# Will this change to a Trainium2 kernel pass its check?

The kernel runs 3 model parts in a row (pe, gru, lumina) on the 8 cores of one Trainium2 chip. It is written with Tile and Bass and kept as a source tree under src/, which a build step joins into one file. The check builds it, runs it in the instruction-level simulator with the race detector on, and compares the outputs with a reference. The source before the change passes.

## The change

~~~diff
--- a/src/lumina/attention.py
+++ b/src/lumina/attention.py
@@ -6,7 +6,6 @@
     nc, sb = k.nc, k.sb
     maxima, rows, probs, done = {}, {}, {}, {}
     turns[2].hold(k.pe)
-    k.pe.after(k.act, v)
     for h in range(HEADS):
         ps = sb.bank(BANKS_MAX[h])
         for t in range(TILES):
@@ -24,6 +23,7 @@
             inst = nc.tensor.matmul(ps[:, t * TOKENS : (t + 1) * TOKENS], lhsT=sb.l_ka[:, h, t * P : (t + 1) * P], rhs=sb.l_qa[:, h], start=True, stop=True)
         k.act.after(k.pe, k.pe.mark(inst))
         probs[h] = k.act.mark(nc.scalar.activation(out=sb.l_PT[:, h].rearrange("p t n -> p (t n)"), in_=ps, func=ACT.Exp, scale=SCALE))
+    k.pe.after(k.act, v)
     row(0)
     row(1)
     score(0)
--- a/src/lumina/plan.py
+++ b/src/lumina/plan.py
@@ -67,12 +67,4 @@
     ("l_y", V0 + 29696, (P, 12, 32), BF, "l_down", "end"),
     ("l_yn", V0 + 30464, (32, 1536), BF, "l_down", "end"),
 )
-AFTER_TRUNK = ("l_recv", "l_h2all", "l_rsall", "l_u", "l_bgu", "l_PT", "l_lnr", "l_rl", "l_m2", "l_send", "l_x2", "l_x2b", "l_c", "l_sq2", "l_rstd", "l_h2", "l_hid", "l_sg", "l_y", "l_yn", "g_yT")
-def trunk_use(rows):
-    return [row[0] for row in rows if row[0] not in AFTER_TRUNK]
-HEADS_USE = ("k_mats", "k_minus", "v_cols", "pe_x2", "pe_y0", "g_hT", "g_w_o", "g_b_o", "g_yT", "l_qa", "l_ka", "l_va", "l_m2", "l_PT", "l_lnr", "l_rl", "l_mix", "l_w_o", "l_send", "l_recv")
-END_USE = (
-    "k_mats", "k_eps", "v_cols", "w_dn_last", "pe_hid", "pe_x2", "pe_y0", "pe_y0n", "g_yT", "g_y1", "l_mod", "l_g2", "l_recv", "l_x2", "l_xT", "l_x2b", "l_c",
-    "l_sq2", "l_rstd", "l_h2", "l_h2all", "l_rsall", "l_w_gate", "l_w_up", "l_w_down", "l_sh2", "l_bgu", "l_u", "l_sg", "l_hid", "l_send", "l_y", "l_yn",
-)
 
--- a/src/schedule.py
+++ b/src/schedule.py
@@ -5,7 +5,7 @@
 from src.common.warm import warm
 from src.gru import layer as gru
 from src.gru.output import rows as rows_of
-from src.lumina import enter, fold, plan, project
+from src.lumina import enter, fold, project
 from src.lumina import layer as lumina
 from src.lumina import mlp as mlp_of_lumina
 from src.pe import layer as pe
@@ -17,7 +17,7 @@
     sb = k.sb
     y0, y0_last, y1 = Rows(k, "y0", 10, 768), Rows(k, "y0_last", 10, 256), Rows(k, "y1", 6, 768)
     y2 = [Rows(k, "y2a", 2, 768), Rows(k, "y2b", 2, 768)]
-    with passage(k, "trunk", plan.trunk_use(sb.rows), (), (y0, y1)):
+    with passage(k, "all", [row[0] for row in sb.rows], (y0, y1), (y0_last, *y2)):
         y, entry, angles = pe.run(k)
         angles.spread(k)
         ones, folded, y0_rows = enter.blank(k), fold.Fold(k), mlp.RowsOf(k, y, banks.of("rows0"))
@@ -41,25 +41,20 @@
         k.x.arrived(k.pool, "nall")
         wide_rows, narrow_rows = (0, sb.pe_y0n[:, 0, 0:768], (k.act, wide)), (8, sb.pe_y0n[0:32, 1, 0:768], (k.act, narrow))
         k.x.to_first([y0.pieces(k, wide_rows, narrow_rows), y1.pieces(k, (4, sb.g_y1[0:32, 1], (k.act, last)))])
-        for out in (y0, y1):
-            out.sent(k)
         turns, v = project.run(k, folded, angles.mark, ones, seventh.some)
-    early = gru.Early(k, g)
-    with passage(k, "heads", plan.HEADS_USE):
+        early, shifted = gru.Early(k, g), []
         lumina.weigh_heads(k, turns, v, early, lambda: mlp.output_chunk(k, y, 7, seventh.ps, seventh.mark))
-    shifted = []
-    sixth = mlp.LateChunk(k, 6, banks.of("down_late"), [(k.dve, k.dve.n)])
-    def send_early():
-        free = (k.act, k.act.n), (k.dve, k.dve.n)
-        mark = early.rows()
-        shifted.append(mlp_of_lumina.shift_columns(k, free))
-        sixth.some(16)
-        k.x.arrived(k.pool, "att1")
-        k.x.to_first([y1.pieces(k, (0, sb.g_y1[0:64, 0], mark))])
-    def send_rows(part, rows, *ready):
-        k.x.to_first([y2[part].pieces(k, (0, rows, *ready))])
-        y2[part].sent(k)
-    with passage(k, "end", plan.END_USE, (y0, y1), (y0_last, *y2)):
+        sixth = mlp.LateChunk(k, 6, banks.of("down_late"), [(k.dve, k.dve.n)])
+        def send_early():
+            free = (k.act, k.act.n), (k.dve, k.dve.n)
+            mark = early.rows()
+            shifted.append(mlp_of_lumina.shift_columns(k, free))
+            sixth.some(16)
+            k.x.arrived(k.pool, "att1")
+            k.x.to_first([y1.pieces(k, (0, sb.g_y1[0:64, 0], mark))])
+        def send_rows(part, rows, *ready):
+            k.x.to_first([y2[part].pieces(k, (0, rows, *ready))])
+            y2[part].sent(k)
         x2 = lumina.middle(k, x, send_early, sixth.some)
         mlp.output_chunk(k, y, 6, sixth.ps, sixth.mark)
         wide, narrow = mlp.late_rows(k, y, banks.of("rows0_late"))
~~~

## Review

The diff merges the passages "trunk", "heads" and "end" of src/schedule.py into one passage "all", and moves k.pe.after(k.act, v) in src/lumina/attention.py. What does src/schedule.py do around these passages, and from where does it import passage?

~~~text
$ cat -n src/schedule.py | sed -n '1,75p'
1	from concourse import mybir
2	from src.common import banks, tables
3	from src.common.results import Rows
4	from src.common.sections import passage
5	from src.common.warm import warm
6	from src.gru import layer as gru
7	from src.gru.output import rows as rows_of
8	from src.lumina import enter, fold, plan, project
9	from src.lumina import layer as lumina
10	from src.lumina import mlp as mlp_of_lumina
11	from src.pe import layer as pe
12	from src.pe import mlp
13	def run(k):
14	    with k.tc.manual_schedule(engines={mybir.EngineType.SP}):
15	        stages(k)
16	def stages(k):
17	    sb = k.sb
18	    y0, y0_last, y1 = Rows(k, "y0", 10, 768), Rows(k, "y0_last", 10, 256), Rows(k, "y1", 6, 768)
19	    y2 = [Rows(k, "y2a", 2, 768), Rows(k, "y2b", 2, 768)]
20	    with passage(k, "trunk", plan.trunk_use(sb.rows), (), (y0, y1)):
21	        y, entry, angles = pe.run(k)
22	        angles.spread(k)
23	        ones, folded, y0_rows = enter.blank(k), fold.Fold(k), mlp.RowsOf(k, y, banks.of("rows0"))
24	        weights = lumina.Late(k)
25	        g, late = gru.run(k, entry, weights.beside, folded, angles.make)
26	        x, free = enter.norm_and_send(k, g, late, lambda: y0_rows.turn(range(3)))
27	        weights.behind()
28	        folded.scale()
29	        folded.weights()
30	        last = rows_of(k, sb.l_xT[:, 0:6], (k.dve, x), banks.of("rows1_late"), sb.g_y1[:, 1], k.act)
31	        y0_rows.turn(range(3, 6))
32	        wide, narrow = y0_rows.copy(slice(0, 768))
33	        for line, mark in free:
34	            k.pe.after(line, mark)
35	        project.seed(k, folded, (0,))
36	        seventh = mlp.LateChunk(k, 7, banks.of("down_last"), [(k.act, last)])
37	        seventh.some(20)
38	        k.pe.after(k.act, narrow)
39	        project.seed(k, folded, (1,))
40	        enter.blank_rows(k)
41	        k.x.arrived(k.pool, "nall")
42	        wide_rows, narrow_rows = (0, sb.pe_y0n[:, 0, 0:768], (k.act, wide)), (8, sb.pe_y0n[0:32, 1, 0:768], (k.act, narrow))
43	        k.x.to_first([y0.pieces(k, wide_rows, narrow_rows), y1.pieces(k, (4, sb.g_y1[0:32, 1], (k.act, last)))])
44	        for out in (y0, y1):
45	            out.sent(k)
46	        turns, v = project.run(k, folded, angles.mark, ones, seventh.some)
47	    early = gru.Early(k, g)
48	    with passage(k, "heads", plan.HEADS_USE):
49	        lumina.weigh_heads(k, turns, v, early, lambda: mlp.output_chunk(k, y, 7, seventh.ps, seventh.mark))
50	    shifted = []
51	    sixth = mlp.LateChunk(k, 6, banks.of("down_late"), [(k.dve, k.dve.n)])
52	    def send_early():
53	        free = (k.act, k.act.n), (k.dve, k.dve.n)
54	        mark = early.rows()
55	        shifted.append(mlp_of_lumina.shift_columns(k, free))
56	        sixth.some(16)
57	        k.x.arrived(k.pool, "att1")
58	        k.x.to_first([y1.pieces(k, (0, sb.g_y1[0:64, 0], mark))])
59	    def send_rows(part, rows, *ready):
60	        k.x.to_first([y2[part].pieces(k, (0, rows, *ready))])
61	        y2[part].sent(k)
62	    with passage(k, "end", plan.END_USE, (y0, y1), (y0_last, *y2)):
63	        x2 = lumina.middle(k, x, send_early, sixth.some)
64	        mlp.output_chunk(k, y, 6, sixth.ps, sixth.mark)
65	        wide, narrow = mlp.late_rows(k, y, banks.of("rows0_late"))
66	        warm(k, banks.of("warm_wo2"), 5)
67	        tables.use(k, tables.SILU)
68	        k.x.arrived(k.pool, "h2b")
69	        y0_last.spread(k, (0, sb.pe_y0n[:, 0, 768:1024], (k.act, wide)), (8, sb.pe_y0n[0:32, 1, 768:1024], (k.act, narrow)))
70	        for out in (y0, y1):
71	            out.arrived(k, k.sp)
72	        k.x.arrived(k.sp, "h2b")
73	        mlp_of_lumina.run(k, x2, shifted[0], (k.act, narrow), send_rows)
74	        y0_last.off(k, k.pool)
75	        k.x.departed(k.pool, k.x.so_far())
~~~

src/schedule.py line 4 imports passage from src.common.sections; lines 44-45 call out.sent for y0 and y1, lines 70-71 out.arrived, and the change keeps the second pair and drops the first. What does passage do with the list of tiles and the two tuples?

~~~text
$ cat -n src/common/sections.py | sed -n '1,60p'
1	from contextlib import contextmanager
2	@contextmanager
3	def passage(k, name, uses, rows=(), sends=()):
4	    lines = (k.pe, k.act, k.dve, k.pool) if uses else ()
5	    done = {(r.got, 1): [r.buf[:, :, :]] for r in rows}
6	    if uses:
7	        fin = k.tc.alloc_semaphore(f"fin_{name}")
8	        done[fin, len(lines)] = k.sb.whole(uses)
9	        done |= {(r.out, 1): [r.buf[:, :, :]] for r in sends}
10	    with k.tc.tile_critical(name=name, done=done):
11	        yield
12	        for line in lines:
13	            line.after(line, line.n)
14	            line.e.nop().then_inc(fin, 1)
~~~

The change also drops out.sent of y0 and y1 from src/schedule.py lines 44-45, and line 3 imports Rows from src.common.results. What do sent, arrived, spread and off of Rows do, and which semaphores do they use?

~~~text
$ cat -n src/common/results.py | sed -n '1,75p'
1	from src.common.names import BF, CORES
2	SLOTS = 16
3	class Rows:
4	    def __init__(self, k, name, blocks, width):
5	        self.name, self.keys, self.by_owner = name, [], False
6	        self.buf = k.nc.dram_tensor(f"rows_{name}", [blocks, CORES, SLOTS, width], BF)
7	        self.got, self.out = (k.tc.alloc_semaphore(f"{word}_{name}") for word in ("got", "out"))
8	    def pieces(self, k, *pieces):
9	        key, parts = f"{self.name}_{len(self.keys)}", []
10	        for at, src, *marks in pieces:
11	            for pair in marks:
12	                k.pool.after(*pair)
13	            blocks = self.buf[at : at + src.shape[0] // SLOTS]
14	            parts.append(([blocks[:, rank] for rank in range(CORES)], src))
15	        self.keys.append(key)
16	        return key, parts
17	    def sent(self, k):
18	        k.nc.gpsimd.nop().then_inc(self.out, 1)
19	    def spread(self, k, *pieces):
20	        for i, (at, src, (line, mark)) in enumerate(pieces):
21	            key, n = f"{self.name}_{i}", src.shape[0]
22	            k.pool.after(line, mark)
23	            dst = self.buf[:, :, :, :].rearrange("i c b d -> (i c b) d").rearrange("(c r) d -> c r d", c=CORES)
24	            k.x.send(key, dst[:, at * SLOTS : at * SLOTS + n], src, apart=True, repeat="R p f -> S R p f")
25	            self.keys.append(key)
26	        self.by_owner = True
27	        self.sent(k)
28	    def off(self, k, line):
29	        for key in self.keys:
30	            k.x.off(line, key)
31	    def arrived(self, k, line):
32	        for key in self.keys:
33	            k.x.arrived(line, key)
34	        line.e.clobber_nop([line.e.lower_ap(self.buf[:, :, :, :])])
35	        line.e.nop().then_inc(self.got, 1)
36	    def store(self, k, out, cols=slice(None), queues=()):
37	        rows, queues = self.buf[:, :, :, :].rearrange("i c b d -> (i c b) d"), queues or (k.nc.sync,)
38	        if self.by_owner:
39	            dst, src = out[:, cols].rearrange("(i c b) d -> c b i d", c=CORES, b=SLOTS), rows.rearrange("(c i b) d -> c b i d", c=CORES, b=SLOTS)
40	            parts = [(dst[c], src[c]) for c in range(CORES)]
41	        else:
42	            dst, src = (ap.rearrange("(r b) d -> b r d", b=SLOTS) for ap in (out[:, cols], rows))
43	            each = src.shape[1] // len(queues)
44	            parts = [(dst[:, at : at + each], src[:, at : at + each]) for at in range(0, src.shape[1], each)]
45	        for i, (out_part, part) in enumerate(parts):
46	            queues[i % len(queues)].dma_start(out=out_part, in_=part, cond=k.pid < 1)
~~~

src/common/sections.py lines 3-14 open a tile_critical whose done map ties tiles to a semaphore fin, and src/common/results.py lines 17-18 show sent increments out while 32-35 show arrived increments got. Which other places in src use passage, tile_critical, trunk_use, the lists of plan, sb.whole or Tile's slots?

~~~text
$ grep -rnE 'passage\(|tile_critical|manual_schedule|_USE|trunk_use|AFTER_TRUNK|plan\.|whole|\.rows\b|tile_pool|\.tile\(|from_tile|\.k = |dma_start|Kernel|clobber_nop' src
src/main.py:20:        self.sb = Arena(tc.nc, [*consts.ROWS, *vectors.ROWS, *pe_plan.ROWS, *gru_plan.ROWS, *lumina_plan.ROWS])
src/pe/first.py:20:            norm.rows(self.k, self.n, t)
src/pe/norm.py:7:        self.stats, self.roots, self.rows, self.turned, self.copied = {}, {}, {}, {}, {}
src/pe/norm.py:27:    s.rows[t] = k.dve.mark(
src/pe/norm.py:34:    k.pe.after(k.dve, s.rows[t])
src/pe/output.py:8:        self.k = k
src/pe/attention.py:18:        self.rows, self.scored, self.weighed, self.divided, self.turned, self.kept = {}, {}, {}, {}, {}, {}
src/pe/attention.py:44:        s.rows[job] = k.act, softmax.max_rows(k, m, marks[0], tiles, s.narrow, sb.pe_qa[64:65, h, t0 : t0 + n], k.act)
src/pe/attention.py:54:        k.pe.after(*s.rows[job])
src/gru/layer.py:27:        k.pe.after(k.act, fold.rows)
src/gru/layer.py:49:        return k.act, output.rows(k, k.sb.g_yT[:, :, :], (k.act, self.kept), banks.of("rows1_early"), k.sb.g_y1[:, 0], k.act)
src/schedule.py:14:    with k.tc.manual_schedule(engines={mybir.EngineType.SP}):
src/schedule.py:20:    with passage(k, "trunk", plan.trunk_use(sb.rows), (), (y0, y1)):
src/schedule.py:48:    with passage(k, "heads", plan.HEADS_USE):
src/schedule.py:54:        mark = early.rows()
src/schedule.py:62:    with passage(k, "end", plan.END_USE, (y0, y1), (y0_last, *y2)):
src/schedule.py:78:    with passage(k, "wide", (), (y0_last,)):
src/schedule.py:81:    with passage(k, "first", (), y2[:1]):
src/schedule.py:84:    with passage(k, "last", (), y2[1:]):
src/common/arena.py:18:        self.rows = list(rows)
src/common/arena.py:19:        for i, a in enumerate(self.rows):
src/common/arena.py:21:            for b in self.rows[:i]:
src/common/arena.py:23:        self._whole = {}
src/common/arena.py:24:        for name, at, shape, dtype, _, _ in self.rows:
src/common/arena.py:25:            self._whole[name] = nc.alloc_sbuf_tensor_at(name, list(shape), dtype, offset=FIRST + at)
src/common/arena.py:26:            setattr(self, name, self._whole[name])
src/common/arena.py:28:    def whole(self, names):
src/common/arena.py:29:        shapes = {name: shape for name, _, shape, _, _, _ in self.rows}
src/common/arena.py:30:        return [*(self._whole[n][tuple(slice(None) for _ in shapes[n])] for n in names), self._psum[:, :]]
src/common/sections.py:3:def passage(k, name, uses, rows=(), sends=()):
src/common/sections.py:8:        done[fin, len(lines)] = k.sb.whole(uses)
src/common/sections.py:10:    with k.tc.tile_critical(name=name, done=done):
src/common/lines.py:23:        engine.dma_start(out=out, in_=in_).then_inc(self.sem, 16)
src/common/stream.py:14:        self.sp.e.dma_start(out=out, in_=in_).then_inc(self.sems[lane], 16)
src/common/results.py:34:        line.e.clobber_nop([line.e.lower_ap(self.buf[:, :, :, :])])
src/common/results.py:46:            queues[i % len(queues)].dma_start(out=out_part, in_=part, cond=k.pid < 1)
src/lumina/plan.py:70:AFTER_TRUNK = ("l_recv", "l_h2all", "l_rsall", "l_u", "l_bgu", "l_PT", "l_lnr", "l_rl", "l_m2", "l_send", "l_x2", "l_x2b", "l_c", "l_sq2", "l_rstd", "l_h2", "l_hid", "l_sg", "l_y", "l_yn", "g_yT")
src/lumina/plan.py:71:def trunk_use(rows):
src/lumina/plan.py:72:    return [row[0] for row in rows if row[0] not in AFTER_TRUNK]
src/lumina/plan.py:73:HEADS_USE = ("k_mats", "k_minus", "v_cols", "pe_x2", "pe_y0", "g_hT", "g_w_o", "g_b_o", "g_yT", "l_qa", "l_ka", "l_va", "l_m2", "l_PT", "l_lnr", "l_rl", "l_mix", "l_w_o", "l_send", "l_recv")
(44 lines in all)
~~~

The grep shows all sb rows placed at fixed offsets by src/common/arena.py and six passages, of which the change merges the first three; no pool tiles are matched. The ends of trunk and heads gave PE, ACT, DVE and Pool each a nop on fin_trunk and fin_heads, likely a barrier. Hazards: an access across the old trunk or heads end that lost its wait; PSUM bank reuse; l_va, l_m2 and l_PT; and the got and out counts. From the hunk: what does src/lumina/attention.py wait for?

~~~text
$ cat -n src/lumina/attention.py | sed -n '1,75p'
1	from src.common import banks, softmax
2	from src.common.names import ACT, AXIS, P
3	from src.lumina.config import HEADS, SCALE, TILES, TOKENS
4	BANKS_MAX, BANKS_ROW, BANKS_SCORE, BANKS_OUT = (banks.of(n) for n in ("l_max", "l_row", "l_score", "l_out"))
5	def run(k, turns, v, beside, idle, spare):
6	    nc, sb = k.nc, k.sb
7	    maxima, rows, probs, done = {}, {}, {}, {}
8	    turns[2].hold(k.pe)
9	    k.pe.after(k.act, v)
10	    for h in range(HEADS):
11	        ps = sb.bank(BANKS_MAX[h])
12	        for t in range(TILES):
13	            inst = nc.tensor.matmul(ps[:, t * TOKENS : (t + 1) * TOKENS], lhsT=sb.l_qa[:, h, t * P : (t + 1) * P], rhs=sb.l_ka[:, h], start=True, stop=True)
14	        k.dve.after(k.pe, k.pe.mark(inst))
15	        maxima[h] = k.dve.mark(nc.vector.reduce_max(out=sb.l_m2[:, 2 * h : 2 * h + 2], in_=ps.rearrange("p (t n) -> p t n", t=TILES), axis=AXIS.X))
16	    ring = softmax.Pass(BANKS_ROW)
17	    def row(h):
18	        copier = (k.act, k.act, k.dve)[h]
19	        rows[h] = copier, softmax.max_rows(k, sb.l_m2[:, 2 * h : 2 * h + 2], maxima[h], TILES, ring, sb.l_qa[64:65, h], copier)
20	    def score(h):
21	        ps = sb.bank(BANKS_SCORE[h])
22	        k.pe.after(*rows[h])
23	        for t in range(TILES):
24	            inst = nc.tensor.matmul(ps[:, t * TOKENS : (t + 1) * TOKENS], lhsT=sb.l_ka[:, h, t * P : (t + 1) * P], rhs=sb.l_qa[:, h], start=True, stop=True)
25	        k.act.after(k.pe, k.pe.mark(inst))
26	        probs[h] = k.act.mark(nc.scalar.activation(out=sb.l_PT[:, h].rearrange("p t n -> p (t n)"), in_=ps, func=ACT.Exp, scale=SCALE))
27	    row(0)
28	    row(1)
29	    score(0)
30	    row(2)
31	    spare()
32	    spared = k.dve.n
33	    score(1)
34	    score(2)
35	    for h in range(HEADS):
36	        k.pe.after(k.dve, spared if h == HEADS - 1 else maxima[h])
37	        beside(h)
38	        for t in range(TILES):
39	            done[h] = softmax.value_unit(k, sb.bank(BANKS_OUT[h])[:, 0:TOKENS], sb.l_va[:, t, h], sb.l_PT[:, h, t], probs[h], t == 0, t == TILES - 1)
40	    idle()
41	    mixed = {}
42	    for group in ((0, 1), (2,)):
43	        slot = group[0] // 2
44	        for h in group:
45	            mine, sums = softmax.halves(h == 1)
46	            k.act.after(k.pe, done[h])
47	            inst = softmax.log(k, sb.l_lnr[mine, slot], sb.bank(BANKS_OUT[h])[sums, 0:TOKENS])
48	        k.act.chain(inst)
49	        rows = slice(0, 64 * len(group))
50	        k.dve.after(k.act, k.act.mark(softmax.inverse(k, sb.l_rl[rows, slot], sb.l_lnr[rows, slot])))
51	        for h in group:
52	            mine = softmax.halves(h == 1)[0]
53	            k.dve.after(k.pe, done[h])
54	            mixed[h] = k.dve.mark(nc.vector.tensor_mul(sb.l_mix[mine, h // 2], sb.bank(BANKS_OUT[h])[mine, 0:TOKENS], sb.l_rl[mine, slot]))
55	    return mixed
~~~

The same hunk raises the question of where the tiles of these phases lie: which rows of src/lumina/plan.py start at V0 or other regions, with which first and last stages?

~~~text
$ grep -rnE '^    \("|^[A-Z0-9_, ]+ = ' src/lumina/plan.py
3:W0 = 68608
4:V0 = 4096
5:L0, L1 = A0, A0 + 29184 + 18048
6:ROWS = (
7:    ("l_w_qkv", W0, (P, 12, 576), BF, "down", "l_qkv"),
8:    ("l_w_o", W0 + 13824, (P, 2, 1536), BF, "down", "l_wo"),
9:    ("l_w_mod", W_DN, (P, 12, 1152), BF, "start", "qkv"),
10:    ("l_w_gate", W0 + 47616, (P, 12, 512), BF, "gru", "l_ff"),
11:    ("l_w_up", W0 + 59904, (P, 12, 512), BF, "gru", "l_ff"),
12:    ("l_w_down", W0 + 72192, (P, 4, 1536), BF, "gru", "l_down"),
13:    ("l_silu", 3264, (P, 12), BF, "start", "wo"),
14:    ("l_modown", 3296, (P, 9), F32, "start", "gru"),
15:    ("l_mod", 3360, (P, 8, 9), F32, "start", "end"),
16:    ("l_g1", 3648, (P, 12), F32, "start", "end"),
17:    ("l_g2", 3712, (P, 12), F32, "start", "end"),
18:    ("l_th", 3776, (P, 12), F32, "start", "gru"),
19:    ("l_c0", 3872, (P, 12), F32, "start", "gru"),
20:    ("l_nT", L0 + 25856, (P, 6, 32), BF, "l_in", "l_in"),
21:    ("l_cx", L0 + 26240, (P, 6, 32), F32, "l_in", "l_in"),
22:    ("l_sqx", L0 + 27008, (P, 6, 32), BF, "l_in", "l_in"),
23:    ("l_rx", L0 + 27392, (P, 2, 32), F32, "l_in", "l_in"),
24:    ("l_nall", L0 + 7680, (P, 8, 6, 32), BF, "up", "l_qkv"),
25:    ("l_sh", 3936, (P, 12), BF, "start", "end"),
26:    ("l_brow", W0 + 22272, (P, 576), BF, "gru", "l_qkv"),
27:    ("l_f0", L0 + 5120, (P, 576), F32, "gru", "l_in"),
28:    ("l_f1", L0 + 10752, (P, 576), F32, "gru", "l_in"),
29:    ("l_f2", L0 + 13056, (P, 576), F32, "gru", "l_in"),
30:    ("l_f3", L0 + 15360, (P, 576), F32, "gru", "l_in"),
31:    ("l_f4", L0 + 52480, (P, 576), F32, "gru", "l_in"),
32:    ("l_f5", W0 + 19968, (P, 576), F32, "gru", "l_in"),
33:    ("l_xT", L1, (P, 12, 32), BF, "l_in", "l_wo"),
34:    ("l_angx", W0 + 84480, (P, 8, 2, 32, 2), BF, "gru", "l_in"),
35:    ("l_angn", L0 + 7424, (P, 2, 2, 32), BF, "up", "l_in"),
36:    ("l_cosT", W0 + 86784, (P, 256), BF, "gru", "l_qkv"),
37:    ("l_sinT", W0 + 87296, (P, 256), BF, "gru", "l_qkv"),
38:    ("l_recv", V0, (P, 8, 384), BF, "l_in", "l_down"),
39:    ("l_h2all", V0 + 6144, (P, 8, 12, 32), BF, "l_in", "l_ff"),
40:    ("l_sq", V0 + 18432, (P, 3, 256), BF, "l_qkv", "l_qkv"),
41:    ("l_rs", V0 + 19968, (P, 3, 256), F32, "l_qkv", "l_qkv"),
42:    ("l_ln", V0 + 23040, (P, 3, 256), F32, "l_qkv", "l_qkv"),
(69 lines in all)
~~~

src/lumina/attention.py lines 8-13 show that the wait on v stood ahead of the max matmuls on the BANKS_MAX banks, which read l_qa and l_ka; after the change turns[2].hold stands alone there. What do turns and v from project.run cover, and on which banks and engines were the last writes of l_qa, l_ka and l_va made?

~~~text
$ cat -n src/lumina/project.py | sed -n '1,80p'
1	from src.common import banks, consts, norm, rope, vectors
2	from src.common.names import ACT, ALU, P
3	from src.lumina.config import EPS, TOKENS, XC
4	BANKS, BANKS_MEAN, BANKS_V = banks.of("pack"), banks.of("mean"), banks.of("l_v")
5	def packs(k):
6	    sb, low, high = k.sb, slice(0, 64), slice(64, 128)
7	    return (
8	        ("lumina_gq", [(low, sb.l_qa[0:64, 0], k.act), (high, sb.l_qa[0:64, 1], k.act)]),
9	        ("lumina_gqk", [(low, sb.l_qa[0:64, 2], k.act), (high, sb.l_ka[0:64, 0], k.act)]),
10	        ("lumina_gk", [(low, sb.l_ka[0:64, 1], k.act), (high, sb.l_ka[0:64, 2], k.dve)]),
11	    )
12	def seed(k, fold, tiles):
13	    for i in range(3) if 0 in tiles else ():
14	        fold.seed(k.sb.bank(BANKS[i])[:, 0:TOKENS], i * P, P, True)
15	    for t in tiles:
16	        fold.seed(k.sb.bank(BANKS_V[t])[:, 0:192], 384, 192, False)
17	def product(k, i, fold):
18	    nc, sb = k.nc, k.sb
19	    ps = sb.bank(BANKS[i])[:, 0:TOKENS]
20	    for c in range(XC):
21	        k.pe.after(k.dve, fold.folded[0, c])
22	        inst = nc.tensor.matmul(ps, lhsT=sb.l_w_qkv[:, c, i * P : (i + 1) * P], rhs=sb.l_nall[:, :, c], start=False, stop=(c == XC - 1), skip_group_check=True)
23	    raw = k.pe.mark(inst)
24	    k.act.after(k.pe, raw)
25	    return raw, k.act.mark(nc.scalar.activation(out=sb.l_sq[:, i], in_=ps, func=ACT.Square))
26	def head_norm(k, i, raw, square, gain):
27	    nc, sb = k.nc, k.sb
28	    ms = sb.bank(BANKS_MEAN[i % 2])[:, 0:TOKENS]
29	    k.pe.after(k.act, square)
30	    mean = k.pe.mark(nc.tensor.matmul(ms, lhsT=sb.k_head[:, :], rhs=sb.l_sq[:, i], start=True, stop=True))
31	    m = norm.root(k, BANKS_MEAN[i % 2], TOKENS, mean, 1, consts.eps(k, EPS), sb.l_ln[:, i], sb.l_rs[:, i])
32	    k.dve.after(k.pe, raw)
33	    k.dve.after(k.act, m)
34	    return k.dve.mark(nc.vector.scalar_tensor_tensor(out=sb.l_qg[:, i], in0=sb.bank(BANKS[i])[:, 0:TOKENS], scalar=vectors.col(k, gain), in1=sb.l_rs[:, i], op0=ALU.mult, op1=ALU.mult))
35	def values(k, fold, t):
36	    nc, sb = k.nc, k.sb
37	    ps = sb.bank(BANKS_V[t])[:, 0:192]
38	    for c in range(XC):
39	        k.pe.after(k.dve, fold.folded[1, c])
40	        for i in range(4):
41	            rows = ps[32 * i : 32 * i + 32]
42	            inst = nc.tensor.matmul(rows, lhsT=sb.l_nall[:, 4 * t + i, c], rhs=sb.l_w_qkv[:, c, 384:576], start=False, stop=(c == XC - 1), skip_group_check=True)
43	    return k.pe.mark(inst)
44	def keep_values(k, t, mark):
45	    nc, sb = k.nc, k.sb
46	    ps = sb.bank(BANKS_V[t])[:, 0:192]
47	    k.act.after(k.pe, mark)
48	    for head in range(3):
49	        at = 64 * (head % 2)
50	        inst = nc.scalar.copy(sb.l_va[:, t, head, at : at + 64], ps[:, 64 * head : 64 * head + 64])
51	    return k.act.mark(inst)
52	def turn(k, i, mark):
53	    return rope.add(k, mark, BANKS[i], TOKENS, k.sb.l_t1[:, i], k.sb.l_t2[:, i], packs(k)[i][1])
54	def angled(k, i, normed):
55	    sb = k.sb
56	    return rope.products(k, sb.l_qg[:, i], (k.dve, normed), sb.l_cosT[:, :], sb.l_sinT[:, :], sb.l_t1[:, i], sb.l_t2[:, i], None)
57	def run(k, fold, tables, ones, fill):
58	    gains = [gain for gain, _ in packs(k)]
59	    k.dve.after(k.act, tables)
60	    k.act.after(k.pool, ones)
61	    k.x.arrived(k.pe, "nall")
62	    raws, squares, marks, turns = {}, {}, {}, {}
63	    for i in range(2):
64	        raws[i], squares[i] = product(k, i, fold)
65	    marks[0] = angled(k, 0, head_norm(k, 0, raws[0], squares[0], gains[0]))
66	    raws[2], squares[2] = product(k, 2, fold)
67	    marks[1] = angled(k, 1, head_norm(k, 1, raws[1], squares[1], gains[1]))
68	    v0 = values(k, fold, 0)
69	    marks[2] = angled(k, 2, head_norm(k, 2, raws[2], squares[2], gains[2]))
70	    v1 = values(k, fold, 1)
71	    turns[0] = turn(k, 0, marks[0])
72	    turns[1] = turn(k, 1, marks[1])
73	    keep_values(k, 0, v0)
74	    fill(6)
75	    turns[2] = turn(k, 2, marks[2])
76	    fill(6)
77	    return turns, keep_values(k, 1, v1)
~~~

The bank names l_max, l_row, l_score and l_out come from src.common.banks in src/lumina/attention.py line 4. Which physical PSUM banks do they name, and which other users share those banks around the end of the trunk?

~~~text
$ cat -n src/common/banks.py | sed -n '1,80p'
1	from src.common.stages import STAGES
2	ROWS = (
3	    ("tile", (0, 1), "start", "qkv", ()),
4	    ("q", (2,), "start", "qkv", ()),
5	    ("k", (3,), "start", "qkv", ()),
6	    ("pair", (4, 5), "start", "qkv", ()),
7	    ("v", (6,), "start", "qkv", ()),
8	    ("spare", (7,), "start", "qkv", ()),
9	    ("max", (0, 1, 2), "att", "att", ()),
10	    ("max_first", (1, 2, 3, 4), "att", "att", ("max",)),
11	    ("score", (3, 4, 5), "att", "att", ("max_first",)),
12	    ("out", (6, 7), "att", "att", ()),
13	    ("own", (1, 2), "att", "att", ("max", "max_first")),
14	    ("wo0", (0,), "att", "att", ("max",)),
15	    ("norm0", (1, 2), "att", "att", ("max", "max_first", "own")),
16	    ("wo1", (0,), "wo", "wo", ()),
17	    ("norm1", (1, 2), "wo", "wo", ()),
18	    ("up0", (3, 4, 0, 1), "wo", "up", ("wo1", "norm1")),
19	    ("wo2", (5,), "wo", "wo", ()),
20	    ("norm2", (6, 7), "wo", "wo", ()),
21	    ("up", (2, 5, 6, 7), "up", "up", ()),
22	    ("down", (0, 1, 2, 3), "down", "down", ()),
23	    ("rows0", (4, 7), "gru_out", "gru_out", ()),
24	    ("gate_rx", (0, 1), "gru", "gru", ()),
25	    ("gate_z", (2, 3), "gru", "gru", ()),
26	    ("gate_h", (4,), "gru", "gru", ()),
27	    ("state", (5, 6), "down", "gru", ()),
28	    ("warm_gru", (7,), "gru", "gru", ()),
29	    ("shift", (7, 3), "gru", "gru", ("gate_z", "warm_gru")),
30	    ("angles", (1,), "gru", "gru", ("gate_rx",)),
31	    ("late", (1, 3), "gru", "gru_out", ("gate_rx", "gate_z", "shift", "angles")),
32	    ("norm_x", (0, 2), "gru_out", "l_in", ()),
33	    ("rows1_late", (5,), "gru_out", "l_in", ()),
34	    ("down_last", (5,), "l_in", "l_qkv", ("rows1_late",)),
35	    ("warm_in", (3,), "l_in", "l_in", ()),
36	    ("pack", (0, 1, 2), "l_qkv", "l_qkv", ()),
37	    ("mean", (3, 4), "l_qkv", "l_qkv", ()),
38	    ("l_v", (6, 7), "l_qkv", "l_qkv", ()),
39	    ("l_score", (0, 1, 2), "l_att", "l_att", ()),
40	    ("l_max", (3, 4, 6), "l_att", "l_att", ()),
41	    ("l_out", (3, 4, 5), "l_att", "l_att", ("l_max",)),
42	    ("l_row", (7, 2), "l_att", "l_att", ("l_score",)),
43	    ("warm_att", (7,), "l_att", "l_att", ("l_row",)),
44	    ("early", (7,), "l_att", "l_att", ("l_row", "warm_att")),
45	    ("part", (0, 1, 2, 6), "l_wo", "l_wo", ()),
46	    ("sum", (7, 0), "l_wo", "l_wo", ("part",)),
47	    ("rows1_early", (2,), "l_wo", "l_wo", ("part",)),
48	    ("l_norm", (3, 4), "l_wo", "l_wo", ()),
49	    ("down_late", (5,), "l_wo", "l_wo", ()),
50	    ("shift2", (6,), "l_wo", "l_wo", ("part",)),
51	    ("warm_wo2", (6,), "l_wo", "l_wo", ("part", "shift2")),
52	    ("rows0_late", (7,), "l_wo", "l_wo", ("sum",)),
53	    ("gate", (0, 2, 3, 5), "l_ff", "l_ff", ()),
54	    ("gated", (1, 6, 4, 7), "l_ff", "l_ff", ()),
55	    ("part2", (0, 1, 2, 6), "l_down", "l_down", ()),
56	    ("sum2", (3, 4), "l_down", "l_down", ()),
57	    ("rows2", (5, 7, 0, 1), "l_down", "l_down", ("part2",)),
58	)
59	def checked(rows):
60	    stage, table = STAGES.index, {}
61	    for i, (name, banks, first, last, _) in enumerate(rows):
62	        for other, others, a, b, _ in rows[:i]:
63	            meet = stage(first) <= stage(b) and stage(a) <= stage(last) and set(banks) & set(others)
64	            assert not meet or other in rows[i][4], (other, name)
65	        table[name] = banks
66	    return table
67	TABLE = checked(ROWS)
68	def of(name):
69	    banks = TABLE[name]
70	    return banks[0] if len(banks) == 1 else banks
~~~

project.py lines 74-77 put v after turns[2]; banks.py lines 38 and 42 give l_v banks 6, 7 and l_row banks 7, 2, so the moved wait still stands ahead of row(0) on bank 7. Line 40 of banks.py puts the third max on bank 6, which project.py line 50 reads on ACT. Still open are the tiles across the removed passage ends; which bytes of lumina's plan are shared?

~~~text
$ cat -n src/lumina/plan.py | sed -n '38,78p'
38	    ("l_recv", V0, (P, 8, 384), BF, "l_in", "l_down"),
39	    ("l_h2all", V0 + 6144, (P, 8, 12, 32), BF, "l_in", "l_ff"),
40	    ("l_sq", V0 + 18432, (P, 3, 256), BF, "l_qkv", "l_qkv"),
41	    ("l_rs", V0 + 19968, (P, 3, 256), F32, "l_qkv", "l_qkv"),
42	    ("l_ln", V0 + 23040, (P, 3, 256), F32, "l_qkv", "l_qkv"),
43	    ("l_qg", V0 + 26112, (P, 3, 256), BF, "l_qkv", "l_qkv"),
44	    ("l_t1", V0 + 27648, (P, 3, 256), BF, "l_qkv", "l_qkv"),
45	    ("l_t2", V0 + 29184, (P, 3, 256), BF, "l_qkv", "l_qkv"),
46	    ("l_qa", W_DN + 19456, (P, 3, 256), BF, "gru", "l_att"),
47	    ("l_ka", W_DN + 20992, (P, 3, 256), BF, "gru", "l_att"),
48	    ("l_va", W_DN + 22528, (P, 2, 3, 128), BF, "gru", "l_att"),
49	    ("l_PT", V0 + 35328, (P, 3, 2, 256), BF, "l_att", "l_att"),
50	    ("l_lnr", V0 + 38400, (P, 2, 256), F32, "l_att", "l_att"),
51	    ("l_rl", V0 + 40448, (P, 2, 256), F32, "l_att", "l_att"),
52	    ("l_m2", V0 + 42496, (P, 6), BF, "l_att", "l_att"),
53	    ("l_mix", V0 + 42528, (P, 2, 256), BF, "l_in", "l_wo"),
54	    ("l_send", V0 + 43552, (P, 8, 12, 32), BF, "l_wo", "l_down"),
55	    ("l_x2", V0 + 18432, (P, 12, 32), F32, "l_wo", "l_down"),
56	    ("l_x2b", V0 + 19968, (P, 12, 32), BF, "l_wo", "l_wo"),
57	    ("l_c", V0 + 20736, (P, 12, 32), F32, "l_wo", "l_wo"),
58	    ("l_sq2", V0 + 22272, (P, 12, 32), BF, "l_wo", "l_wo"),
59	    ("l_rstd", V0 + 23040, (P, 2, 32), F32, "l_wo", "l_wo"),
60	    ("l_rsall", V0 + 33536, (P, 8, 32), F32, "l_in", "l_ff"),
61	    ("l_u", V0 + 19968, (P, 2, 256), F32, "l_ff", "l_ff"),
62	    ("l_sh2", 1312, (P, 12), BF, "start", "end"),
63	    ("l_bgu", 1280, (P, 8), F32, "start", "end"),
64	    ("l_h2", V0 + 23296, (P, 12, 32), BF, "l_wo", "l_wo"),
65	    ("l_hid", V0 + 24064, (P, 4, 256), BF, "l_ff", "l_down"),
66	    ("l_sg", V0 + 26112, (P, 2, 256), F32, "l_ff", "l_ff"),
67	    ("l_y", V0 + 29696, (P, 12, 32), BF, "l_down", "end"),
68	    ("l_yn", V0 + 30464, (32, 1536), BF, "l_down", "end"),
69	)
70	AFTER_TRUNK = ("l_recv", "l_h2all", "l_rsall", "l_u", "l_bgu", "l_PT", "l_lnr", "l_rl", "l_m2", "l_send", "l_x2", "l_x2b", "l_c", "l_sq2", "l_rstd", "l_h2", "l_hid", "l_sg", "l_y", "l_yn", "g_yT")
71	def trunk_use(rows):
72	    return [row[0] for row in rows if row[0] not in AFTER_TRUNK]
73	HEADS_USE = ("k_mats", "k_minus", "v_cols", "pe_x2", "pe_y0", "g_hT", "g_w_o", "g_b_o", "g_yT", "l_qa", "l_ka", "l_va", "l_m2", "l_PT", "l_lnr", "l_rl", "l_mix", "l_w_o", "l_send", "l_recv")
74	END_USE = (
75	    "k_mats", "k_eps", "v_cols", "w_dn_last", "pe_hid", "pe_x2", "pe_y0", "pe_y0n", "g_yT", "g_y1", "l_mod", "l_g2", "l_recv", "l_x2", "l_xT", "l_x2b", "l_c",
76	    "l_sq2", "l_rstd", "l_h2", "l_h2all", "l_rsall", "l_w_gate", "l_w_up", "l_w_down", "l_sh2", "l_bgu", "l_u", "l_sg", "l_hid", "l_send", "l_y", "l_yn",
77	)
~~~

For the same passage ends, src/lumina/attention.py lines 41-55 leave mixed on DVE and schedule.py line 40 calls enter.blank_rows before nall. Where in src are l_mix, l_send, l_recv, l_PT, l_xT, g_yT, the blanks and Turn.hold written, read or waited for?

~~~text
$ grep -rnE 'sb\.(l_mix|l_send|l_recv|l_PT|l_xT|l_x2|g_yT|l_c|l_sq2)\b|memset|memzero|def (hold|blank|blank_rows|middle|weigh_heads|value_unit)|\.hold\(' src
src/pe/first.py:7:def blank(k, i):
src/pe/first.py:12:    return k.pool.chain(k.nc.gpsimd.memset(part, value))
src/pe/first.py:23:    def blank(self, *parts):
src/pe/layer.py:42:        k.sp.after(k.pool, k.pool.mark(nc.gpsimd.memset(sb.pe_xo[:, 1], 0.0)))
src/pe/project.py:78:        before.hold(k.pe)
src/pe/attention.py:61:def hold(k, s, job):
src/pe/attention.py:108:        p.turns[0, which].hold(k.pe)
src/pe/attention.py:114:        p.turns[i, 1].hold(k.pe)
src/gru/layer.py:46:        self.kept = k.act.mark(k.nc.scalar.copy(k.sb.g_yT[:, :, :], self.part.banks[0]))
src/gru/layer.py:49:        return k.act, output.rows(k, k.sb.g_yT[:, :, :], (k.act, self.kept), banks.of("rows1_early"), k.sb.g_y1[:, 0], k.act)
src/gru/state.py:31:def blank(k):
src/gru/state.py:32:    return k.pool.chain(k.nc.gpsimd.memset(k.sb.g_hT[:, :, :, :], 0.0))
src/schedule.py:30:        last = rows_of(k, sb.l_xT[:, 0:6], (k.dve, x), banks.of("rows1_late"), sb.g_y1[:, 1], k.act)
src/common/consts.py:26:    nc.gpsimd.memset(sb.k_neghalf[:, :], -0.5)
src/common/consts.py:27:    nc.gpsimd.memset(sb.k_32th[:, :], 1 / 32)
src/common/consts.py:29:        inst = nc.gpsimd.memset(sb.k_eps[:, i : i + 1], eps)
src/common/rope.py:32:    def hold(self, line):
src/common/softmax.py:45:def value_unit(k, out, values, probs, probs_mark, first, last):
src/lumina/reduce.py:7:    dst, src = k.sb.l_send[:, :, m], ps.rearrange("p (s t) -> p s t", t=OWN)
src/lumina/reduce.py:17:            dst = k.sb.l_recv[:, :, :].rearrange("p r (m t) -> p r m t", t=OWN)[:, :, chunks].rearrange("p r m t -> p r (m t)")
src/lumina/reduce.py:18:            k.x.scatter(f"{key}{i}", dst, k.sb.l_send[:, :, chunks].rearrange("p s m t -> p s (m t)"), (k.pool, behind))
src/lumina/reduce.py:24:        inst = k.nc.tensor.matmul(ps, lhsT=k.sb.k_ident[:, :], rhs=k.sb.l_recv[:, r, cols], start=(r == 0), stop=(r == 7))
src/lumina/output.py:18:        return nc.tensor.matmul(banks_of(m), lhsT=w, rhs=sb.l_mix[:, chunk], start=chunk == 0, stop=chunk == 1)
src/lumina/output.py:33:        x2 = sb.l_x2[:, chunks]
src/lumina/output.py:35:        rounded = k.dve.mark(nc.vector.tensor_add(sb.l_x2b[:, chunks], x2, sb.l_xT[:, chunks]))
src/lumina/output.py:36:        x2_mark = k.dve.mark(nc.vector.tensor_add(x2, x2, sb.l_xT[:, chunks]))
src/lumina/output.py:44:        k, x2_mark, sb.l_x2[:, :, :], total, sb.l_c[:, :, :], sb.l_sq2[:, :, :], sb.l_rstd[:, 1], sb.l_rstd[:, 0], KC, OWN, WIDTH,
src/lumina/layer.py:22:def weigh_heads(k, turns, v, early, spare):
src/lumina/layer.py:26:def middle(k, x, idle, fill):
src/lumina/mlp.py:86:            k.pe.after(k.dve, k.dve.mark(nc.vector.scalar_tensor_tensor(out=y, in0=sums[:, m - chunks.start], scalar=gate, in1=sb.l_x2[:, m], op0=ALU.mult, op1=ALU.add)))
src/lumina/enter.py:13:        x = k.dve.mark(nc.vector.tensor_copy(sb.l_xT[:, chunks], late.banks[i]))
src/lumina/enter.py:14:        parts += [(sb.l_xT[:, c], k.dve, x) for c in range(3 * i, 3 * i + 3)]
src/lumina/enter.py:20:    centred = k.dve.mark(nc.vector.scalar_tensor_tensor(out=sb.l_cx[:, :, :], in0=mean, scalar=-1.0 / GRU_WIDTH, in1=sb.l_xT[:, 0:XC], op0=ALU.mult, op1=ALU.add))
src/lumina/enter.py:31:    k.pool.mark(nc.gpsimd.tensor_copy(sb.l_xT[:, XC:], sb.l_xT[:, 0:XC]))
src/lumina/enter.py:44:def blank_rows(k):
src/lumina/enter.py:46:    k.pool.mark(k.nc.gpsimd.memset(k.sb.l_mix[64:128, 1], 0.0))
src/lumina/enter.py:47:def blank(k):
src/lumina/enter.py:51:    nc.gpsimd.memset(sb.l_qa[64:128, :, :], 0.0)
src/lumina/enter.py:52:    k.pool.chain(nc.gpsimd.memset(sb.l_ka[64:128, :, :], 1.0))
src/lumina/enter.py:53:    k.pool.chain(nc.gpsimd.memset(sb.l_va[:, :, :, :], 1.0))
(45 lines in all)
~~~

The grep shows Pool memsets l_mix[64:128, 1] at src/lumina/enter.py:46 and copies l_xT[:, XC:] at line 31, both with marks not kept there; readers are src/lumina/output.py:18, 35 and 36. In attention.py line 54 DVE writes l_mix[mine]. The printed plan rows put l_PT, l_lnr, l_rl, l_m2 at V0+35328 to 42508 clear of those V0 rows. Which line does the reader at line 18 wait for?

~~~text
$ cat -n src/lumina/output.py | sed -n '1,50p'
1	from src.common import banks, consts, norm
2	from src.common.names import P
3	from src.common.warm import warm
4	from src.lumina import mod, reduce
5	from src.lumina.config import EPS, GATE_A, KC, OWN, PARTS, TOKENS, WIDTH
6	BANKS, BANKS_SUM, BANKS_NORM, BANK_SPARE = (banks.of(n) for n in ("part", "sum", "l_norm", "warm_wo2"))
7	def partials(k, mixed):
8	    nc, sb = k.nc, k.sb
9	    spreads, banks_of = [], lambda m: sb.bank(BANKS[m % 4])[:, 0:TOKENS]
10	    for i in range(2):
11	        k.stream.wait(k.pe, f"l_w_o{i}")
12	    def product(m, chunk):
13	        if m >= 4 and chunk == 0:
14	            k.pe.after(*spreads[m - 4])
15	        for h in ((0, 1), (2,))[chunk]:
16	            k.pe.after(k.dve, mixed[h])
17	        w = sb.l_w_o[:, chunk, m * P : (m + 1) * P]
18	        return nc.tensor.matmul(banks_of(m), lhsT=w, rhs=sb.l_mix[:, chunk], start=chunk == 0, stop=chunk == 1)
19	    for m in range(4):
20	        product(m, 0)
21	    for m in range(KC):
22	        if m >= 4:
23	            product(m, 0)
24	        mark = k.pe.mark(product(m, 1))
25	        spreads.append(reduce.spread(k, m, banks_of(m), mark))
26	        reduce.send(k, "att", spreads, "nall")
27	def finish(k, x_mark, idle, fill):
28	    nc, sb = k.nc, k.sb
29	    idle()
30	    parts = []
31	    k.dve.after(k.dve, x_mark)
32	    for part, chunks in enumerate(PARTS):
33	        x2 = sb.l_x2[:, chunks]
34	        reduce.gated(k, "att", part, BANKS_SUM[part], GATE_A, x2)
35	        rounded = k.dve.mark(nc.vector.tensor_add(sb.l_x2b[:, chunks], x2, sb.l_xT[:, chunks]))
36	        x2_mark = k.dve.mark(nc.vector.tensor_add(x2, x2, sb.l_xT[:, chunks]))
37	        parts += [(sb.l_x2b[:, m], k.dve, rounded) for m in range(chunks.start, chunks.stop)]
38	    total = norm.sums(k, parts, BANKS_NORM[0], OWN)
39	    def gather(part, mark):
40	        chunks = PARTS[part]
41	        k.pool.after(k.dve, mark)
42	        k.x.gather(f"h2{'ab'[part]}", sb.l_h2all[:, :, chunks].rearrange("p r c t -> p r (c t)"), sb.l_h2[:, chunks].rearrange("p c t -> p (c t)"), (k.pool, "att1"))
43	    steps = norm.split_norm(
44	        k, x2_mark, sb.l_x2[:, :, :], total, sb.l_c[:, :, :], sb.l_sq2[:, :, :], sb.l_rstd[:, 1], sb.l_rstd[:, 0], KC, OWN, WIDTH,
45	        consts.eps(k, EPS), BANKS_NORM, sb.l_h2[:, :, :], sb.l_g2[:, :], PARTS, gather,
46	    )
47	    next(steps)
48	    warm(k, BANK_SPARE, 3)
49	    k.pool.after(k.act, norm.finish(steps))
50	    k.x.gather("root", sb.l_rsall[:, :, :], sb.l_rstd[:, 0])
~~~

The two Pool writes at src/lumina/enter.py lines 31 and 46 need a path to the readers on PE and DVE. What surrounds them, and does any later wait on Pool or its chain reach those marks, for instance through the nall send?

~~~text
$ cat -n src/lumina/enter.py | sed -n '1,56p'
1	from src.common import banks, consts, norm, rope
2	from src.common.lines import Batch
3	from src.common.names import ACT, ALU, P
4	from src.lumina import load
5	from src.lumina.config import EPS, GRU_WIDTH, OWN, XC
6	BANK_ANGLES, BANKS_NORM = banks.of("angles"), banks.of("norm_x")
7	def norm_and_send(k, g, late, idle):
8	    nc, sb = k.nc, k.sb
9	    parts, n = [], OWN
10	    for i in range(2):
11	        chunks = slice(3 * i, 3 * i + 3)
12	        k.dve.after(k.pe, late.add(g, i))
13	        x = k.dve.mark(nc.vector.tensor_copy(sb.l_xT[:, chunks], late.banks[i]))
14	        parts += [(sb.l_xT[:, c], k.dve, x) for c in range(3 * i, 3 * i + 3)]
15	    row = lambda ap: ap.unsqueeze(1).broadcast_to([P, XC, n])
16	    k.dve.after(k.pe, norm.sums(k, parts, BANKS_NORM[0], n))
17	    k.dve.after(k.dve, x)
18	    idle()
19	    mean = row(sb.bank(BANKS_NORM[0])[:, 0:n])
20	    centred = k.dve.mark(nc.vector.scalar_tensor_tensor(out=sb.l_cx[:, :, :], in0=mean, scalar=-1.0 / GRU_WIDTH, in1=sb.l_xT[:, 0:XC], op0=ALU.mult, op1=ALU.add))
21	    k.act.after(k.dve, centred)
22	    squared = k.act.mark(nc.scalar.activation(out=sb.l_sqx[:, :, :], in_=sb.l_cx[:, :, :], func=ACT.Square))
23	    total = norm.sums(k, [(sb.l_sqx[:, c], k.act, squared) for c in range(XC)], BANKS_NORM[1], n)
24	    root = norm.root(k, BANKS_NORM[1], n, total, GRU_WIDTH, consts.eps(k, EPS), sb.l_rx[:, 1], sb.l_rx[:, 0])
25	    k.dve.after(k.act, root)
26	    k.dve.after(k.dve, centred)
27	    normed = k.dve.mark(nc.vector.tensor_mul(sb.l_nT[:, :, :], sb.l_cx[:, :, :], row(sb.l_rx[:, 0])))
28	    k.pool.after(k.dve, normed)
29	    k.pool.after(k.pool, k.pool.n)
30	    k.pool.after(k.dve, x)
31	    k.pool.mark(nc.gpsimd.tensor_copy(sb.l_xT[:, XC:], sb.l_xT[:, 0:XC]))
32	    k.x.gather("nall", sb.l_nall[:, :, :, :].rearrange("p r c t -> p r (c t)"), sb.l_nT[:, :, :].rearrange("p c t -> p (c t)"), (k.pool, "mod"), apart=True)
33	    return x, ((k.act, root), (k.dve, normed))
34	def load_angles(k):
35	    batch = Batch(k.tc, "l_angles")
36	    load.angles(k, batch)
37	    return batch
38	def spread_angles(k, batch):
39	    sb = k.sb
40	    batch.done(k.pool)
41	    k.pool.after(k.pe, k.down_done)
42	    angles = rope.Tables(sb.l_angx, BANK_ANGLES)
43	    return angles.spread(k, [(sb.l_angn[:, i], out[:, :].rearrange("p (c s b) -> p s c b", s=2, b=16)) for i, out in enumerate((sb.l_cosT, sb.l_sinT))])
44	def blank_rows(k):
45	    k.pool.after(k.pool, k.pool.n)
46	    k.pool.mark(k.nc.gpsimd.memset(k.sb.l_mix[64:128, 1], 0.0))
47	def blank(k):
48	    nc, sb = k.nc, k.sb
49	    k.pool.after(k.pe, k.down_done)
50	    k.pool.after(k.pool, k.pool.n)
51	    nc.gpsimd.memset(sb.l_qa[64:128, :, :], 0.0)
52	    k.pool.chain(nc.gpsimd.memset(sb.l_ka[64:128, :, :], 1.0))
53	    k.pool.chain(nc.gpsimd.memset(sb.l_va[:, :, :, :], 1.0))
54	    return k.pool.mark(nc.gpsimd.memset(sb.l_w_o[64:128, 1], 0.0))
~~~

output.py lines 15-18 show PE waiting for mixed on DVE, and enter.py lines 44-46 show the Pool memset of l_mix[64:128, 1] whose mark blank_rows does not return. The wait of project.py line 60 takes ones, the earlier mark of enter.py line 54. The path from l_xT's copy, and lines of Early, Turn.hold and the exchange, were not read. Does the check report the l_mix pair?

## Verdict

1. The change joins passages trunk, heads and end, drops sent for y0 and y1, and moves the wait on v behind the max matmuls.
2. Before, src/common/sections.py lines 12-14 drained PE, ACT, DVE and Pool into fin_trunk; the next passage likely waited for it. Now that drain stands once, at the end.
3. Moved wait: bank 7, l_row's first (banks.py:42), is still behind v. Bank 6 is read by keep_values(0), which stands on ACT before turns[2] (project.py:73-75). This closes only if hold waits for turns[2]'s ACT mark; hold was not read, likely closed.
4. Results: y0 and y1 keep arrived, which increments got once (results.py:35; schedule.py:70-71). Tile's handling of done was not read; likely harmless.
5. l_mix: Pool zeroes l_mix[64:128, 1] (enter.py:46), after the nall gather was issued (schedule.py:26, 40). PE reads l_mix[:, 1] at output.py:18, behind mixed[2] on DVE (line 16) and l_w_o. DVE's write of mixed waits for ACT and PE (attention.py:50-54). PE's nall wait (project.py:61) concerns a gather issued before the memset; ones is an earlier mark. No line read orders the memset before PE's read; the trunk's end likely did. It weighs most and likely fires.
6. l_xT[:, XC:], copied by Pool (enter.py:31) and read by DVE (output.py:35-36), stands open as well; the exchange may order it.
7. Early's lines, unread, could still hold a Pool wait. The outcome is likely a data race on l_mix.

Forecast: data race.

## The check

~~~text
tile_stack_pe_gru_lumina.py: 47 modules, 2419 lines
E   concourse.bass_interp.WorkerRaceCondition: Worker process crashed during simulation: 1 (exit code 1), 2 (exit code 1), 3 (exit code 1), 4 (exit code 1), 5 (exit code 1), 6 (exit code 1), 7 (exit code 1), 8 (exit code 1)
E   Worker 1 raised bass_rust.RaceCondition: Single-core race (core 0)
E   READ(timed_kernel/l_mix_221) without proper synchronization with prior op WRITE(timed_kernel/l_mix_221) which is Pool instruction #84, but this READ is only synchronized with Pool instructions through #82.
E   Prior Instruction I-4219 :  PL Memset wait:S[line_pool]>=61 out=[dt.bfloat16@timed_kernel/l_mix_221_set+33024:[[512, 64], [1, 256]]] mode=Const constant=0  update:S[line_pool]++1 layer=timed_kernel
E   Current Instruction I-5253 :  PE Matmult wait:S[line_dve]>=212 out=[dt.float32@psum_banks_set:[[4096, 128], [1, 256]]] in=[dt.bfloat16@timed_kernel/l_mix_221_set+256:[[512, 128], [1, 256]], dt.bfloat16@timed_kernel/l_w_o_176_set+1536:[[3072, 128], [1, 128]]] start_tensor_calc=False stop_tensor_calc=True tile_size=(128, 128) tile_position=(0, 0)  update:S[line_pe]++1 layer=timed_kernel
E   Prior WRITE AP: PhysicalAccessPattern(ap=[[512, 64], [1, 256]], offset=33024, dtype=dt.bfloat16, dynamic_ap_info=None, memref='timed_kernel/l_mix_221', memsetref='timed_kernel/l_mix_221_set', shape_register=None, bass_ap=None)
E   Current READ AP: PhysicalAccessPattern(ap=[[512, 128], [1, 256]], offset=256, dtype=dt.bfloat16, dynamic_ap_info=None, memref='timed_kernel/l_mix_221', memsetref='timed_kernel/l_mix_221_set', shape_register=None, bass_ap=None)
E   Shadow view of prior WRITE:2162
E   Shadow view of current READ:2433
E   Prior Instruction Traceback:
E     File "test_sim_stack_pe_gru_lumina.py", line 1161, in test_tile_stack_pe_gru_lumina
E       _rtest()
E     File "test_sim_stack_pe_gru_lumina.py", line 867, in test_tile_stack_pe_gru_lumina
E       _ret = tile_stack_pe_gru_lumina_kernel(tc, ins, outs)
E     File "src/main.py:35, in tile_stack_pe_gru_lumina_kernel
E       schedule__run(k)
E     File "src/schedule.py:15, in schedule__run
E       schedule__stages(k)
E     File "src/schedule.py:40, in schedule__stages
E       lumina_enter__blank_rows(k)
E     File "src/lumina/enter.py:46, in lumina_enter__blank_rows
E       k.pool.mark(k.nc.gpsimd.memset(k.sb.l_mix[64:128, 1], 0.0))
E   Current Instruction Traceback:
E     File "test_sim_stack_pe_gru_lumina.py", line 1161, in test_tile_stack_pe_gru_lumina
E       _rtest()
E     File "test_sim_stack_pe_gru_lumina.py", line 867, in test_tile_stack_pe_gru_lumina
E       _ret = tile_stack_pe_gru_lumina_kernel(tc, ins, outs)
E     File "src/main.py:35, in tile_stack_pe_gru_lumina_kernel
E       schedule__run(k)
E     File "src/schedule.py:15, in schedule__run
E       schedule__stages(k)
E     File "src/schedule.py:46, in schedule__stages
E       lumina_layer__weigh_heads(k, turns, v, early, lambda: pe_mlp__output_chunk(k, y, 7, seventh.ps, seventh.mark))
E     File "src/lumina/layer.py:25, in lumina_layer__weigh_heads
E       lumina_output__partials(k, mixed)
E     File "src/lumina/output.py:24, in lumina_output__partials
E       mark = k.pe.mark(product(m, 1))
E     File "src/lumina/output.py:18, in product
E       return nc.tensor.matmul(banks_of(m), lhsT=w, rhs=sb.l_mix[:, chunk], start=chunk == 0, stop=chunk == 1)
E   caused by RuntimeError: in instruction I-5253: OpDebugInfo(OpDebugInfoData { op_name: None, tensorizer_id: None, filename: Some("tile_stack_pe_gru_lumina.py"), lineno: Some(1214), bass_funcname: Some("lumina_output__partials.<locals>.product"), kernel_name: Some("test_tile_stack_pe_gru_lumina:timed_kernel"), 
E   (The other workers' errors are in this exception's `raised`, and on stderr.)
1 failed
~~~

## Finding the cause

The check names the l_mix pair: Pool memset #84 of src/lumina/enter.py:46 against the PE matmul of src/lumina/output.py:18, PE being ordered through Pool #82. A repair can use a mark returned by blank_rows. What do mark, after and chain return and count in src/common/lines.py?

~~~text
$ cat -n src/common/lines.py | sed -n '1,75p'
1	class Line:
2	    def __init__(self, tc, engine, name):
3	        self.e, self.name = engine, name
4	        self.sem = tc.alloc_semaphore(f"line_{name}")
5	        self.n = 0
6	        self.seen = {}
7	    def mark(self, inst):
8	        inst.then_inc(self.sem, 1)
9	        self.n += 1
10	        return self.n
11	    def chain(self, inst):
12	        value = self.mark(inst)
13	        self.after(self, value)
14	        return value
15	    def after(self, line, value):
16	        if value and self.seen.get(line.name, 0) < value:
17	            self.e.wait_ge(line.sem, value)
18	            self.seen[line.name] = value
19	class Batch:
20	    def __init__(self, tc, name):
21	        self.name, self.sem, self.n = name, tc.alloc_semaphore(f"batch_{name}"), 0
22	    def load(self, engine, out, in_):
23	        engine.dma_start(out=out, in_=in_).then_inc(self.sem, 16)
24	        self.n += 16
25	        return self
26	    def done(self, line):
27	        if line.seen.get(self.name, 0) < self.n:
28	            line.e.wait_ge(self.sem, self.n)
29	            line.seen[self.name] = self.n
~~~

The other pair left open is the copy of l_xT[:, XC:] at src/lumina/enter.py:31 against src/lumina/output.py:35-36. Which lines of src wait for Pool on another engine, or issue Pool work whose mark could be dropped?

~~~text
$ grep -rnE 'after\(k\.pool|k\.pool|gpsimd' src
src/main.py:16:        self.pool, self.sp = Line(tc, nc.gpsimd, "pool"), Line(tc, nc.sync, "sp")
src/pe/first.py:11:    k.pool.after(k.pool, k.pool.n)
src/pe/first.py:12:    return k.pool.chain(k.nc.gpsimd.memset(part, value))
src/pe/first.py:52:        self.loads.angles[min(i, 1)].done(self.k.pool)
src/pe/first.py:61:        self.p.silu = mod.condition(k, (k.pool, k.cols))
src/pe/first.py:153:        k.pe.after(k.pool, k.cols)
src/pe/norm.py:19:    k.pool.after(k.dve, s.stats[t])
src/pe/norm.py:20:    k.pool.chain(nc.gpsimd.tensor_scalar_add(rs, sb.v_mv[:, slot, 1:2], EPS))
src/pe/norm.py:21:    s.roots[t] = k.pool.mark(consts.inverse_root(k, rs, 1))
src/pe/norm.py:24:    k.dve.after(k.pool, s.roots[t])
src/pe/output.py:21:            k.dve.after(k.pool, k.cols)
src/pe/layer.py:41:        k.pool.after(k.dve, projected.turns[2, 0].raw)
src/pe/layer.py:42:        k.sp.after(k.pool, k.pool.mark(nc.gpsimd.memset(sb.pe_xo[:, 1], 0.0)))
src/pe/mlp.py:48:    k.pool.after(k.dve, mark)
src/pe/mlp.py:50:    k.x2_moved = k.pool.mark(k.nc.gpsimd.tensor_add(k.sb.pe_x2[:, :, cols], k.sb.pe_x2e[:, :, cols], bias))
src/pe/mlp.py:61:    k.dve.after(k.pool, k.x2_moved)
src/pe/attention.py:104:        k.pool.after(*pair)
src/pe/attention.py:109:    k.pe.after(k.pool, p.blank)
src/gru/layer.py:10:            k.stream.pieces(key, parts, [(k.pe, mark), (k.pool, k.x2_moved), (k.dve, k.x2_read)])
src/gru/layer.py:14:        k.pool.after(line, mark)
src/gru/state.py:28:    k.act.after(k.pool, blank)
src/gru/state.py:29:    k.dve.after(k.pool, blank)
src/gru/state.py:32:    return k.pool.chain(k.nc.gpsimd.memset(k.sb.g_hT[:, :, :, :], 0.0))
src/gru/load.py:16:    batch.load(nc.gpsimd, sb.g_b_in[:, :], ins["gru_b_in"][:].rearrange("(r n) -> r n", r=1))
src/gru/load.py:17:    batch.load(nc.gpsimd, sb.g_b_o[:, :], ins["gru_b_o"][:].rearrange("(r n) -> r n", r=1))
src/gru/load.py:21:            batch.load(nc.gpsimd, sb.g_hb[at : at + 16, :], ins["gru_h0"][:, EACH * j : EACH * (j + 1)])
src/schedule.py:41:        k.x.arrived(k.pool, "nall")
src/schedule.py:53:            k.x.arrived(k.pool, "att1")
src/schedule.py:63:        k.x.arrived(k.pool, "h2b")
src/schedule.py:69:        y0_last.off(k, k.pool)
src/schedule.py:70:        k.x.departed(k.pool, k.x.so_far())
src/common/norm.py:42:        k.pool.after(self.line, self.squared)
src/common/norm.py:43:        self.gained = k.pool.chain(nc.gpsimd.tensor_mul(self.c, self.c, self.wide(gain)))
src/common/norm.py:49:        k.dve.after(k.pool, self.gained)
src/common/sections.py:4:    lines = (k.pe, k.act, k.dve, k.pool) if uses else ()
src/common/results.py:12:                k.pool.after(*pair)
src/common/results.py:18:        k.nc.gpsimd.nop().then_inc(self.out, 1)
src/common/results.py:22:            k.pool.after(line, mark)
src/common/consts.py:26:    nc.gpsimd.memset(sb.k_neghalf[:, :], -0.5)
src/common/consts.py:27:    nc.gpsimd.memset(sb.k_32th[:, :], 1 / 32)
(84 lines in all)
~~~

The traceback runs through src/lumina/layer.py:25 inside weigh_heads. What other work and waits does weigh_heads hold?

~~~text
$ cat -n src/lumina/layer.py | sed -n '1,40p'
1	from src.lumina import attention, enter, load, output
2	def prefetch_early(k):
3	    for key, out, in_ in load.output_weights(k):
4	        k.stream.push(key, out, in_, [(k.pe, k.up_done[7])])
5	class Late:
6	    def __init__(self, k):
7	        self.k, self.free, self.loads = k, [(k.pe, k.down_done)], load.mlp_weights(k)
8	    def beside(self):
9	        for key, pieces in self.loads[:2]:
10	            self.k.stream.pieces(key, pieces, self.free, 4)
11	    def behind(self):
12	        self.k.x.off(self.k.sp, "nall")
13	        for key, pieces in self.loads[2:]:
14	            self.k.stream.pieces(key, pieces, self.free, 4)
15	class Angles:
16	    def __init__(self, k):
17	        self.batch, self.mark = enter.load_angles(k), None
18	    def spread(self, k):
19	        self.turn = enter.spread_angles(k, self.batch)
20	    def make(self):
21	        self.mark = self.turn()
22	def weigh_heads(k, turns, v, early, spare):
23	    mixed = attention.run(k, turns, v, early.seed, early.make, spare)
24	    early.keep()
25	    output.partials(k, mixed)
26	def middle(k, x, idle, fill):
27	    return output.finish(k, x, idle, fill)
~~~

gru.Early(k, g) is called in src/schedule.py between the old passages and its rows method writes g_y1. Which tiles does it read and write, and behind which marks?

~~~text
$ cat -n src/gru/layer.py | sed -n '1,60p'
1	from src.common import banks, tables
2	from src.common.lines import Batch
3	from src.common.warm import warm
4	from src.gru import load, output, state, steps
5	def prefetch(k, between):
6	    up, first = k.up_done, load.input_weights(k)
7	    between = [(key, [(out, in_)]) for key, out, in_ in between]
8	    for items, mark in ((first[:3], k.wo_done), (first[3:], up[0]), (load.recurrent_weights(k), up[3]), (between, up[7]), (load.output_weights(k), up[7])):
9	        for key, parts in items:
10	            k.stream.pieces(key, parts, [(k.pe, mark), (k.pool, k.x2_moved), (k.dve, k.x2_read)])
11	def small_loads(k, free):
12	    batch = Batch(k.tc, "gru_small")
13	    for line, mark in free:
14	        k.pool.after(line, mark)
15	    load.small(k, batch)
16	    return batch
17	class Entry:
18	    def __init__(self, k, small):
19	        self.k, self.g, self.small, self.blank = k, steps.Steps(), small, state.blank(k)
20	    def chunk(self, c, mark):
21	        if c == 0:
22	            state.first(self.k, self.g, self.small, self.blank)
23	        self.last = mark
24	def run(k, entry, start, fold, angles):
25	    g, late = entry.g, output.Output(k, 2, 1, banks.of("late"))
26	    def seed():
27	        k.pe.after(k.act, fold.rows)
28	        warm(k, banks.of("warm_gru"), 2)
29	        late.seed()
30	    def beside(parts):
31	        return lambda: [part() for part in parts]
32	    fills = {3: (fold.scale, fold.scale), 4: (fold.scale, fold.scale), 5: (fold.scale, fold.keep_shift)}
33	    steps.run(k, g, entry.last, {0: start, 4: beside((angles, fold.shift)), 5: seed}, fills)
34	    tables.use(k, tables.ATTENTION)
35	    return g, late
36	class Early:
37	    def __init__(self, k, g):
38	        self.k, self.g, self.part = k, g, output.Output(k, 0, 2, (banks.of("early"),))
39	    def seed(self, i):
40	        self.part.seed((i,))
41	    def make(self):
42	        self.made = self.part.add(self.g, 0)
43	    def keep(self):
44	        k = self.k
45	        k.act.after(k.pe, self.made)
46	        self.kept = k.act.mark(k.nc.scalar.copy(k.sb.g_yT[:, :, :], self.part.banks[0]))
47	    def rows(self):
48	        k = self.k
49	        return k.act, output.rows(k, k.sb.g_yT[:, :, :], (k.act, self.kept), banks.of("rows1_early"), k.sb.g_y1[:, 0], k.act)
~~~

src/common/lines.py lines 7-18 show mark returning the count of the semaphore and after waiting for it; layer.py and gru/layer.py show no Pool wait in their printed heads code. The memset waits for Pool's earlier marks (enter.py:45), so its mark covers the copy of enter.py:31 too. Does one PE wait before the heads cure the pair?

The message names a read of l_mix by the PE matmul of src/lumina/output.py:18 that is not ordered behind the Pool memset of src/lumina/enter.py:46 (Pool #84, PE synchronized through #82). blank_rows marks the memset but does not return the mark; partials waits for the streams of l_w_o, and product for mixed on DVE and, from m = 4 on, for the spread of m - 4. Before the change the end of passage trunk, where PE, ACT, DVE and Pool incremented fin_trunk (src/common/sections.py:12-14), likely stood between the memset and the heads. The hunk of src/schedule.py that folds trunk, heads and end into the one passage "all" removed it. The copy of l_xT[:, XC:], which output.py:35-36 reads, bears an earlier Pool mark than the memset.

~~~diff
--- a/src/lumina/enter.py
+++ b/src/lumina/enter.py
@@ -43,7 +43,7 @@
     return angles.spread(k, [(sb.l_angn[:, i], out[:, :].rearrange("p (c s b) -> p s c b", s=2, b=16)) for i, out in enumerate((sb.l_cosT, sb.l_sinT))])
 def blank_rows(k):
     k.pool.after(k.pool, k.pool.n)
-    k.pool.mark(k.nc.gpsimd.memset(k.sb.l_mix[64:128, 1], 0.0))
+    return k.pool.mark(k.nc.gpsimd.memset(k.sb.l_mix[64:128, 1], 0.0))
 def blank(k):
     nc, sb = k.nc, k.sb
     k.pool.after(k.pe, k.down_done)
--- a/src/schedule.py
+++ b/src/schedule.py
@@ -37,12 +37,13 @@
         seventh.some(20)
         k.pe.after(k.act, narrow)
         project.seed(k, folded, (1,))
-        enter.blank_rows(k)
+        blanked = enter.blank_rows(k)
         k.x.arrived(k.pool, "nall")
         wide_rows, narrow_rows = (0, sb.pe_y0n[:, 0, 0:768], (k.act, wide)), (8, sb.pe_y0n[0:32, 1, 0:768], (k.act, narrow))
         k.x.to_first([y0.pieces(k, wide_rows, narrow_rows), y1.pieces(k, (4, sb.g_y1[0:32, 1], (k.act, last)))])
         turns, v = project.run(k, folded, angles.mark, ones, seventh.some)
         early, shifted = gru.Early(k, g), []
+        k.pe.after(k.pool, blanked)
         lumina.weigh_heads(k, turns, v, early, lambda: mlp.output_chunk(k, y, 7, seventh.ps, seventh.mark))
         sixth = mlp.LateChunk(k, 6, banks.of("down_late"), [(k.dve, k.dve.n)])
         def send_early():
~~~

The l_mix race should go away, and the copy of l_xT reaches DVE through PE's marks of the max matmuls. The check likely passes; another access that the removed passage ends ordered could still be reported.

~~~text
tile_stack_pe_gru_lumina.py: 47 modules, 2420 lines
E   concourse.bass_interp.WorkerRaceCondition: Worker process crashed during simulation: 1 (exit code 1), 2 (exit code 1), 3 (exit code 1), 4 (exit code 1), 5 (exit code 1), 6 (exit code 1), 7 (exit code 1), 8 (exit code 1)
E   Worker 1 raised bass_rust.PsumBankConflict: PSUM bank conflict (core 0): Activation READ(psum_banks) and the earlier PE WRITE(psum_banks) both use PSUM bank 2, partitions 0-31, and nothing orders them: the earlier instruction is PE instruction #2648 and engine Activation is only synchronized with PE instructions through #2645. Two engines may not access one 2048-byte PSUM bank within the same 32-partition quadrant at the same time, reads included and whether or not their bytes overlap (here partitions 0-63 on PE and 0-127 on Activation): the bank is one single-ported RAM per partition and the hardware does not arbitrate. On trn2 the NEFF runs to completion and NRT reports TRAINIUM_NC_ERROR_TYPE_PSUM_COLLISION (NRT_EXEC_COMPLETED_WITH_ERR, code 1004), a colliding read can return corrupted data and a colliding Activation or DVE write is mostly dropped; measured for every pairing of a PE write, an Activation read or write and a DVE read or write in one block, clean across quadrants and across banks. Order the two with a semaphore wait, or put them on different banks. (neuron-cc's sc
E   Prior Instruction I-5312 :  PE Matmult out=[dt.bfloat16@psum_banks_set+2048:[[8192, 64], [1, 128]]] in=[dt.bfloat16@timed_kernel/k_mats_94_set:[[512, 128], [1, 128]], dt.bfloat16@timed_kernel/g_yT_174_set:[[384, 128], [1, 64]]] start_tensor_calc=True stop_tensor_calc=True is_transpose=True tile_size=(128, 64) tile_position=(0, 0)  layer=timed_kernel
E   Current Instruction I-5303 : ACT TensorCopy wait:S[line_pe]>=330 out=[dt.bfloat16@timed_kernel/l_send_222_set+320:[[3072, 128], [384, 8], [1, 32]]] in=[dt.float32@psum_banks_set+1024:[[4096, 128], [1, 256]]]  update:S[line_act]++1 layer=timed_kernel
E   Prior WRITE AP: PhysicalAccessPattern(ap=[[8192, 64], [1, 128]], offset=2048, dtype=dt.bfloat16, dynamic_ap_info=None, memref='psum_banks', memsetref='psum_banks_set', shape_register=None, bass_ap=None)
E   Current READ AP: PhysicalAccessPattern(ap=[[4096, 128], [1, 256]], offset=1024, dtype=dt.float32, dynamic_ap_info=None, memref='psum_banks', memsetref='psum_banks_set', shape_register=None, bass_ap=None)
E   Prior Instruction Traceback:
E     File "test_sim_stack_pe_gru_lumina.py", line 1161, in test_tile_stack_pe_gru_lumina
E       _rtest()
E     File "test_sim_stack_pe_gru_lumina.py", line 867, in test_tile_stack_pe_gru_lumina
E       _ret = tile_stack_pe_gru_lumina_kernel(tc, ins, outs)
E     File "src/main.py:35, in tile_stack_pe_gru_lumina_kernel
E       schedule__run(k)
E     File "src/schedule.py:15, in schedule__run
E       schedule__stages(k)
E     File "src/schedule.py:59, in schedule__stages
E       x2 = lumina_layer__middle(k, x, send_early, sixth.some)
E     File "src/lumina/layer.py:27, in lumina_layer__middle
E       return lumina_output__finish(k, x, idle, fill)
E     File "src/lumina/output.py:29, in lumina_output__finish
E       idle()
E     File "src/schedule.py:51, in send_early
E       mark = early.rows()
E     File "src/gru/layer.py:49, in rows
E       return k.act, gru_output__rows(k, k.sb.g_yT[:, :, :], (k.act, self.kept), common_banks__of("rows1_early"), k.sb.g_y1[:, 0], k.act)
E     File "src/gru/output.py:41, in gru_output__rows
E       inst = k.nc.tensor.transpose(ps[:, m * common_names__P : (m + 1) * common_names__P], x[:, m], k.sb.k_ident[:, :])
E   Current Instruction Traceback:
E     File "test_sim_stack_pe_gru_lumina.py", line 1161, in test_tile_stack_pe_gru_lumina
E       _rtest()
E     File "test_sim_stack_pe_gru_lumina.py", line 867, in test_tile_stack_pe_gru_lumina
E       _ret = tile_stack_pe_gru_lumina_kernel(tc, ins, outs)
E     File "src/main.py:35, in tile_stack_pe_gru_lumina_kernel
E       schedule__run(k)
E     File "src/schedule.py:15, in schedule__run
E       schedule__stages(k)
E     File "src/schedule.py:47, in schedule__stages
E       lumina_layer__weigh_heads(k, turns, v, early, lambda: pe_mlp__output_chunk(k, y, 7, seventh.ps, seventh.mark))
E     File "src/lumina/layer.py:25, in lumina_layer__weigh_heads
E       lumina_output__partials(k, mixed)
...
E       spreads.append(lumina_reduce__spread(k, m, banks_of(m), mark))
E     File "src/lumina/reduce.py:11, in lumina_reduce__spread
E       return line, line.mark(copy(dst, src))
E   (The other workers' errors are in this exception's `raised`, and on stderr.)
1 failed
~~~

The l_mix pair is no longer named; the next pair is the ACT copy of src/lumina/reduce.py:11 reading PSUM bank 2 and the PE transpose of src/gru/output.py:41. banks.py lines 45 and 47 place part and rows1_early both on bank 2. Which engines copy the partials in spread, and what do the later matmuls of gated wait for?

~~~text
$ cat -n src/lumina/reduce.py | sed -n '1,45p'
1	from src.common.names import P
2	from src.lumina import mod
3	from src.lumina.config import OWN, PARTS
4	def count(part):
5	    return PARTS[part].stop - PARTS[part].start
6	def spread(k, m, ps, mark):
7	    dst, src = k.sb.l_send[:, :, m], ps.rearrange("p (s t) -> p s t", t=OWN)
8	    line, copy = ((k.act, k.nc.scalar.copy), (k.dve, k.nc.vector.tensor_copy))[m % 2]
9	    line.after(k.pe, mark)
10	    k.x.departed(line, k.send_free)
11	    return line, line.mark(copy(dst, src))
12	def send(k, key, spreads, behind):
13	    for i, chunks in enumerate(PARTS):
14	        if len(spreads) == chunks.stop:
15	            for line, mark in spreads[-2:]:
16	                k.pool.after(line, mark)
17	            dst = k.sb.l_recv[:, :, :].rearrange("p r (m t) -> p r m t", t=OWN)[:, :, chunks].rearrange("p r m t -> p r (m t)")
18	            k.x.scatter(f"{key}{i}", dst, k.sb.l_send[:, :, chunks].rearrange("p s m t -> p s (m t)"), (k.pool, behind))
19	def total(k, key, part, bank):
20	    cols, n = slice(PARTS[part].start * OWN, PARTS[part].stop * OWN), count(part) * OWN
21	    ps = k.sb.bank(bank)[:, 0:n]
22	    k.x.arrived(k.pe, f"{key}{part}")
23	    for r in range(8):
24	        inst = k.nc.tensor.matmul(ps, lhsT=k.sb.k_ident[:, :], rhs=k.sb.l_recv[:, r, cols], start=(r == 0), stop=(r == 7))
25	    return ps.rearrange("p (m t) -> p m t", t=OWN), k.pe.mark(inst)
26	def gated(k, key, part, bank, which, out):
27	    sums, mark = total(k, key, part, bank)
28	    gate = mod.vector(k, which, PARTS[part].start, count(part)).unsqueeze(2).broadcast_to([P, count(part), OWN])
29	    k.dve.after(k.pe, mark)
30	    return k.dve.chain(k.nc.vector.tensor_mul(out, sums, gate))
~~~

The named transpose stands in rows of src/gru/output.py. Which marks does it wait for before it writes the bank?

~~~text
$ cat -n src/gru/output.py | sed -n '1,50p'
1	from src.common.names import P
2	from src.gru.config import FIRST_BLOCK, KC, SEQ
3	PAIR = 2 * SEQ
4	class Output:
5	    def __init__(self, k, first, pairs, banks):
6	        self.k, self.first, self.pairs, self.n, self.each = k, first, pairs, PAIR * pairs, KC // len(banks)
7	        self.banks = [k.sb.bank(bank)[:, 0 : self.each * self.n].rearrange("p (m t) -> p m t", t=self.n) for bank in banks]
8	    def seed(self, parts=(0, 1)):
9	        k, sb, x0 = self.k, self.k.sb, SEQ * FIRST_BLOCK + PAIR * self.first
10	        chunk = [self.banks[m // self.each][:, m % self.each] for m in range(KC)]
11	        for m in range(KC) if 0 in parts else ():
12	            rhs = sb.pe_y0[:, m, x0 : x0 + self.n]
13	            k.nc.tensor.matmul(chunk[m], lhsT=sb.k_ident[:, :], rhs=rhs, start=m % self.each == 0, stop=False, skip_group_check=True)
14	        for m in range(KC) if 1 in parts else ():
15	            lhs = sb.g_b_o[:, m * P : (m + 1) * P]
16	            k.nc.tensor.matmul(chunk[m], lhsT=lhs, rhs=sb.k_ones[0:1, 0 : self.n], start=False, stop=False, skip_group_check=True)
17	        for i in range(8):
18	            k.stream.wait(k.pe, f"g_w_o{i}")
19	    def add(self, g, i):
20	        k, sb = self.k, self.k.sb
21	        last = 2 * (self.first + self.pairs)
22	        for chunks, line, marks in ((range(4), k.act, g.heads), (range(4, KC), k.dve, g.tails)):
23	            k.pe.after(line, marks[last])
24	            for m in range(self.each):
25	                at = (self.each * i + m) * P
26	                for c in chunks:
27	                    lhs = sb.g_w_o[:, c, at : at + P]
28	                    inst = self.product(i, m, lhs, c)
29	        return k.pe.mark(inst)
30	    def product(self, i, m, lhs, c):
31	        at = 64 * self.first + 48
32	        rhs = self.k.sb.g_hT[:, c].rearrange("p s b -> p (s b)")[:, at : at + 64 * self.pairs - 32]
33	        if self.pairs == 2:
34	            rhs = self.k.sb.g_hT[:, c, 1:5].rearrange("p (i s) b -> p i (s b)", i=2)[:, :, 16:48]
35	        return self.k.nc.tensor.matmul(self.banks[i][:, m], lhsT=lhs, rhs=rhs, start=False, stop=c == KC - 1, skip_group_check=True)
36	def rows(k, x, mark, bank, out, line):
37	    n = x.shape[2]
38	    ps = k.sb.bank_bf(bank)[0:n, 0 : KC * P]
39	    k.pe.after(*mark)
40	    for m in range(KC):
41	        inst = k.nc.tensor.transpose(ps[:, m * P : (m + 1) * P], x[:, m], k.sb.k_ident[:, :])
42	    line.after(k.pe, k.pe.mark(inst))
43	    return line.mark((k.nc.scalar.copy if line is k.act else k.nc.vector.tensor_copy)(out[0:n], ps))
~~~

The sixth chunk and late_rows also stand behind the removed heads end. What do LateChunk, output_chunk and late_rows in src/pe/mlp.py wait for?

~~~text
$ cat -n src/pe/mlp.py | sed -n '52,131p'
52	    k.dve.after(k.pe, mark)
53	    y[m] = k.dve.mark(
54	        k.nc.vector.scalar_tensor_tensor(
55	            out=k.sb.pe_y0[:, m], in0=ps, scalar=vectors.col(k, "pe_ls_m", m), in1=k.sb.pe_x2[:, m], op0=ALU.mult, op1=ALU.add
56	        )
57	    )
58	def down(k, act, follow):
59	    nc, sb = k.nc, k.sb
60	    y = {}
61	    k.dve.after(k.pool, k.x2_moved)
62	    for m in range(NOW):
63	        ps = sb.bank(BANKS_DOWN[m % 4])[:, 0:OWN]
64	        k.pe.after(k.act, act[HC // 2])
65	        k.pe.after(k.dve, y.get(m - 4))
66	        for j in range(HC):
67	            if m == 0:
68	                k.pe.after(k.act, act[j])
69	                if j % 4 == 0:
70	                    k.stream.wait(k.pe, f"w_dn{j // 4}")
71	            inst = nc.tensor.matmul(ps, lhsT=sb.w_dn[:, j, m * P : (m + 1) * P], rhs=sb.pe_hid[:, j], start=(j == 0), stop=(j == HC - 1))
72	        output_chunk(k, y, m, ps, k.pe.mark(inst))
73	        follow(m, y[m])
74	    k.down_done = k.pe.n
75	    return y
76	class LateChunk:
77	    def __init__(self, k, m, bank, free=()):
78	        self.k, self.free, self.next = k, free, 0
79	        self.ps, self.cols = k.sb.bank(bank)[:, 0:OWN], slice((m - NOW) * P, (m - NOW + 1) * P)
80	    def some(self, count=HC):
81	        k = self.k
82	        if not self.next:
83	            k.stream.wait(k.pe, "w_dn_last")
84	            for pair in self.free:
85	                k.pe.after(*pair)
86	        for j in range(self.next, min(self.next + count, HC)):
87	            inst = k.nc.tensor.matmul(self.ps, lhsT=k.sb.w_dn_last[:, j, self.cols], rhs=k.sb.pe_hid[:, j], start=(j == 0), stop=(j == HC - 1), skip_group_check=True)
88	        self.next += count
89	        if self.next >= HC:
90	            self.mark = k.pe.mark(inst)
91	class RowsOf:
92	    def __init__(self, k, y, banks):
93	        self.k, self.y = k, y
94	        self.a, self.b = k.sb.bank_bf(banks[0]), k.sb.bank_bf(banks[1])[0:32]
95	    def turn(self, chunks):
96	        k, sb = self.k, self.k.sb
97	        for m in chunks:
98	            k.pe.after(k.dve, self.y[m])
99	            k.nc.tensor.transpose(self.a[:, m * P : (m + 1) * P], sb.pe_y0[:, m, 0:P], sb.k_ident[:, :])
100	            inst = k.nc.tensor.transpose(self.b[:, m * P : (m + 1) * P], sb.pe_y0[:, m, P:OWN], sb.k_ident[:, :])
101	        self.turned = k.pe.mark(inst)
102	    def copy(self, cols):
103	        k, sb = self.k, self.k.sb
104	        k.act.after(k.pe, self.turned)
105	        wide = k.act.mark(k.nc.scalar.copy(sb.pe_y0n[:, 0, cols], self.a[:, cols]))
106	        return wide, k.act.mark(k.nc.scalar.copy(sb.pe_y0n[0:32, 1, cols], self.b[:, cols]))
107	def late_rows(k, y, bank):
108	    nc, sb, n = k.nc, k.sb, (KC - NOW) * P
109	    a, b, cols = sb.bank_bf(bank)[:, 0:n], sb.bank_bf(bank)[0:32, n : 2 * n], slice(NOW * P, KC * P)
110	    for m in range(NOW, KC):
111	        k.pe.after(k.dve, y[m])
112	        at = slice((m - NOW) * P, (m - NOW + 1) * P)
113	        nc.tensor.transpose(a[:, at], sb.pe_y0[:, m, 0:P], sb.k_ident[:, :])
114	        inst = nc.tensor.transpose(b[:, at], sb.pe_y0[:, m, P:OWN], sb.k_ident[:, :])
115	    k.act.after(k.pe, k.pe.mark(inst))
116	    wide = k.act.mark(nc.scalar.copy(sb.pe_y0n[:, 0, cols], a))
117	    return wide, k.act.mark(nc.scalar.copy(sb.pe_y0n[0:32, 1, cols], b))
~~~

send_early passes free, the ACT and DVE counts, to shift_columns of src/lumina/mlp.py. Where do these waits stand, and on which engine?

~~~text
$ cat -n src/lumina/mlp.py | sed -n '1,60p'
1	from src.common import banks
2	from src.common.names import ACT, ALU, P
3	from src.lumina import mod, reduce
4	from src.lumina.config import GATE_M, HC, KC, PARTS, TOKENS
5	BANKS_GATE, BANKS_UP, BANKS_DOWN, BANKS_SUM, BANKS_ROWS, BANK_SHIFT = (banks.of(n) for n in ("gate", "gated", "part2", "sum2", "rows2", "shift2"))
6	AHEAD = 3
7	def shift_columns(k, free):
8	    nc, sb, ps = k.nc, k.sb, k.sb.bank(BANK_SHIFT)[:, 0 : 2 * HC]
9	    for pair in (*free, (k.dve, k.gains)):
10	        k.pe.after(*pair)
11	    for i, (key, w) in enumerate((("l_gate", sb.l_w_gate), ("l_up", sb.l_w_up))):
12	        for i_half in range(2):
13	            k.stream.wait(k.pe, f"{key}{i_half}")
14	        for j in range(HC):
15	            for c in range(KC):
16	                out = ps[:, HC * i + j : HC * i + j + 1]
17	                inst = nc.tensor.matmul(out, lhsT=w[:, c, j * P : (j + 1) * P], rhs=sb.l_sh2[:, c : c + 1], start=(c == 0), stop=(c == KC - 1))
18	    k.dve.after(k.pe, k.pe.mark(inst))
19	    return k.dve.mark(nc.vector.tensor_copy(sb.l_bgu[:, :], ps))
20	def hidden(k, shifted, past):
21	    nc, sb = k.nc, k.sb
22	    hid, half = {}, PARTS[0].stop
23	    root = sb.l_rsall[:, :, :].rearrange("p r t -> p (r t)")
24	    k.act.after(k.dve, shifted)
25	    k.dve.after(k.dve, shifted)
26	    def products(w, ps, j, chunks):
27	        for c in chunks:
28	            inst = nc.tensor.matmul(ps, lhsT=w[:, c, j * P : (j + 1) * P], rhs=sb.l_h2all[:, :, c], start=(c == 0), stop=(c == KC - 1), skip_group_check=True)
29	        return inst
30	    pairs = [(j, *(sb.bank(banks_of[j])[:, 0:TOKENS] for banks_of in (BANKS_GATE, BANKS_UP))) for j in range(HC)]
31	    k.x.arrived(k.pe, "h2a")
32	    for j, gate, up in pairs:
33	        products(sb.l_w_gate, gate, j, range(half))
34	        if j == HC // 2:
35	            k.pe.after(*past)
36	        products(sb.l_w_up, up, j, range(half))
37	    k.x.arrived(k.pe, "h2b")
38	    k.x.arrived(k.dve, "root")
39	    for j, gate, up in pairs:
40	        sg, u = sb.l_sg[:, j % 2], sb.l_u[:, j % 2]
41	        k.dve.after(k.pe, k.pe.mark(products(sb.l_w_gate, gate, j, range(half, KC))))
42	        k.dve.after(k.dve, hid.get(j - 2))
43	        k.act.after(k.dve, k.dve.mark(nc.vector.tensor_mul(sg, gate, root)))
44	        silu = k.act.mark(nc.scalar.activation(out=sg, in_=sg, func=ACT.Silu, bias=sb.l_bgu[:, j : j + 1], scale=1.0))
45	        k.dve.after(k.pe, k.pe.mark(products(sb.l_w_up, up, j, range(half, KC))))
46	        k.dve.chain(nc.vector.tensor_mul(u, up, root))
47	        k.dve.after(k.act, silu)
48	        bias = sb.l_bgu[:, HC + j : HC + j + 1]
49	        hid[j] = k.dve.mark(nc.vector.scalar_tensor_tensor(out=sb.l_hid[:, j], in0=u, scalar=bias, in1=sg, op0=ALU.add, op1=ALU.mult))
50	    return hid
51	def run(k, x2_mark, shifted, past, follow):
52	    nc, sb = k.nc, k.sb
53	    hid = hidden(k, shifted, past)
54	    k.send_free = k.x.so_far()
55	    k.stream.wait(k.pe, "l_down")
56	    spreads = []
57	    def product(m, j):
58	        k.pe.after(k.dve, hid[j])
59	        w, out = sb.l_w_down[:, j, m * P : (m + 1) * P], sb.bank(BANKS_DOWN[m % 4])[:, 0:TOKENS]
60	        return nc.tensor.matmul(out, lhsT=w, rhs=sb.l_hid[:, j], start=(j == 0), stop=(j == HC - 1))
~~~

gru/output.py line 39 waits for the one mark it is given, kept, which gru/layer.py:44-46 and lumina/layer.py:24-25 set before partials. reduce.py line 8 puts spreads of even m on ACT, and output.py:9 takes BANKS[m % 4] of (0, 1, 2, 6), so the copy of m = 10 reads bank 2. lumina/mlp.py lines 9-10 wait for free on PE after rows. Does the ACT half of free, taken ahead of rows, order the pair?

The message names PSUM bank 2: the PE transpose of src/gru/output.py:41 writes it, the ACT copy of src/lumina/reduce.py:11 reads it, and nothing orders the two. banks.py:45 and 47 give bank 2 to both part and rows1_early. rows waits for early.kept, an ACT mark set in layer.py:24 before partials (line 25) adds its copies, so the copy of m = 10 (10 % 4 = 2, ACT by reduce.py:8) has no wait ahead of the transpose. Passage heads ended between the two in the old src/schedule.py, and its end likely made PE wait. The hunk that removes that passage set it off. free in send_early holds the ACT count that includes these copies, but shift_columns takes it after rows.

~~~diff
--- a/src/schedule.py
+++ b/src/schedule.py
@@ -48,6 +48,7 @@
         sixth = mlp.LateChunk(k, 6, banks.of("down_late"), [(k.dve, k.dve.n)])
         def send_early():
             free = (k.act, k.act.n), (k.dve, k.dve.n)
+            k.pe.after(*free[0])
             mark = early.rows()
             shifted.append(mlp_of_lumina.shift_columns(k, free))
             sixth.some(16)
~~~

PE waits for ACT's copies of the partials before the transposes into bank 2, so this conflict should go away. The check likely passes, with tiles of the last phase not all followed.

~~~text
tile_stack_pe_gru_lumina.py: 47 modules, 2421 lines
Relative error of output 0 in the simulator: 2.944e-03
Relative error of output 1 in the simulator: 4.072e-03
Relative error of output 2 in the simulator: 4.547e-03
1 passed
~~~

The fix was run again with one part left out at a time (lines of the changed kernel):
- src/lumina/enter.py:46: needed; without it: E   concourse.bass_interp.WorkerRaceCondition: Worker process crashed during simulation: 1 (exit code 1), 2 (exit code 1), 3 (exit code 1), 4 (exit code 1), 5 (exit code 1), 6 (exit code 1), 7 (exit c
- src/schedule.py:40: needed; without it: E   NameError: name 'blanked' is not defined
- src/schedule.py:46: needed; without it: E   concourse.bass_interp.WorkerRaceCondition: Worker process crashed during simulation: 1 (exit code 1), 2 (exit code 1), 3 (exit code 1), 4 (exit code 1), 5 (exit code 1), 6 (exit code 1), 7 (exit c
- src/schedule.py:50: needed; without it: E   concourse.bass_interp.WorkerRaceCondition: Worker process crashed during simulation: 1 (exit code 1), 2 (exit code 1), 3 (exit code 1), 4 (exit code 1), 5 (exit code 1), 6 (exit code 1), 7 (exit c

## Why

The change folds passages trunk, heads and end of src/schedule.py into one, so no passage end separates their accesses. The first run named Pool's memset of l_mix (src/lumina/enter.py:46) and PE's matmul (src/lumina/output.py:18). With a PE wait on the memset's mark, the next run named PSUM bank 2: ACT's copy (src/lumina/reduce.py:11) and PE's transpose (src/gru/output.py:41). With PE also waiting for ACT's count, the check passed; leaving out either wait brought a WorkerRaceCondition. No run restored a single passage end.

The first try slipped in curing l_mix alone: early.kept, for which the transpose waits, is marked before output.partials adds its copies.

On l_mix and bank 2, these accesses held with a passage end or an explicit wait between them, and failed with neither.

Read before the verdict: src/schedule.py:1-75, src/common/sections.py:1-60, src/common/results.py:1-75, src/lumina/attention.py:1-75, src/lumina/project.py:1-80, src/common/banks.py:1-80, src/lumina/plan.py:38-78, src/lumina/output.py:1-50, src/lumina/enter.py:1-56.
